# Will this change to a Trainium2 kernel pass its check?

The kernel runs 3 model parts in a row (gptneo, difft, gpt2xl) on the 8 cores of one Trainium2 chip. It is written with Tile and Bass and kept as a source tree under src/, which a build step joins into one file. The check builds it, runs it in the instruction-level simulator with the race detector on, and compares the outputs with a reference. The source before the change passes.

## The change

~~~diff
--- a/src/common/sems.py
+++ b/src/common/sems.py
@@ -6,7 +6,7 @@
     "at_pe", "at_v", "at_x",
     "ex_pe", "ex_v", "ex_a",
     "res", "res_pe", "fin",
-    "cut_pe", "cut_v", "cut_a", "tab_pe", "tab_v",
+    "cut_v", "tab_pe", "tab_v",
     "hc", "rt_v", "ds_pe", "ds_v", "ds_x", "ds_w", "dw_pe", "dw_v", "dm_a", "sg_a",
     "in_v", "in_a", "q_v", "xa_pe", "xa_v", "xa_a", "f_v", "f_a", "f_r",
     "tx0", "tx1", "txh0", "txh1", "txy", "txx",
--- a/src/difft/plan.py
+++ b/src/difft/plan.py
@@ -48,7 +48,8 @@
         *(Load("d_w" + n, getattr(m, "d_w" + n)[:], matrix(k, n), gate) for n in "qkv"), Load("d_wo", m.d_wo[:], matrix(k, "o", E), gate),
     ]
 def gate_loads(k, gate):
-    return [Load("d_gate", k.m.d_gate[:], matrix(k, "mgate"), gate), Load("d_up", k.m.d_up[:], matrix(k, "mup"), gate)]
-def down_load(k, gate):
-    return [Load("d_dn", k.m.d_dn[:], matrix(k, "mdown"), gate)]
+    return [Load("d_gate", k.m.d_gate[:], matrix(k, "mgate"), gate)]
+def ffn_loads(k, gate):
+    gate = [*gate, (k.s.ag_i1, 16)]
+    return [Load("d_up", k.m.d_up[:], matrix(k, "mup"), gate), Load("d_dn", k.m.d_dn[:], matrix(k, "mdown"), gate)]
 
--- a/src/difft/prep.py
+++ b/src/difft/prep.py
@@ -1,22 +1,23 @@
-from src.common.ctx import ACT, ALU, BF16
+from src.common.ctx import ACT, ALU, BF16, G
 from src.common.stream import landed
 from src.difft.config import CUT, E, MIX_GAIN, T
 from src.loads import J
 def cut(k, at, n):
-    m, s, dve = k.m, k.s, k.dve
+    m, s, dve, b = k.m, k.s, k.dve, n % G
     lam = m.lamc[:].rearrange("p (i j) -> p i j", j=2)
     dve.tensor_tensor(out=m.lamp[:], in0=lam[:, :, 0], in1=lam[:, :, 1], op=ALU.mult).then_inc(s.cut_v, 1)
     k.pe.wait_ge(s.cut_v, 1)
-    k.pe.matmul(k.bank[7][:, :2], m.ones[:E, :], m.lamp[:], start=True, stop=True).then_inc(s.cut_pe, 1)
-    k.act.wait_ge(s.cut_pe, 1)
-    k.act.activation(out=m.lame[:], in_=k.bank[7][:, :2], func=ACT.Exp).then_inc(s.cut_a, 1)
-    dve.wait_ge(s.cut_a, 1)
+    k.pe.wait_ge(s.gfree[b], n // G)
+    k.pe.matmul(k.bank[b][:, :2], m.ones[:E, :], m.lamp[:], start=True, stop=True).then_inc(s.gfull[b], 1)
+    k.act.wait_ge(s.gfull[b], n // G + 1)
+    k.act.activation(out=m.lame[:], in_=k.bank[b][:, :2], func=ACT.Exp).then_inc(s.gfree[b], 1)
+    dve.wait_ge(s.gfree[b], n // G + 1)
     dve.memset(m.cutv[:], 1.0).then_inc(s.cut_v, 1)
     dve.wait_ge(s.cut_v, 2)
     dve.scalar_tensor_tensor(
         out=m.cutv[:, 1:2], in0=m.lame[:, 1:2], scalar=-CUT, in1=m.lame[:, 0:1], op0=ALU.add, op1=ALU.subtract
     ).then_inc(s.cut_v, 1)
-    k.pe.wait_ge(s.cut_a, 1)
+    return n + 1
 def tables(k, at, n):
     m, s, pe, dve = k.m, k.s, k.pe, k.dve
     for name in ("cos0", "cos1", "sin0", "sin1"):
--- a/src/gpt2xl/plan.py
+++ b/src/gpt2xl/plan.py
@@ -11,12 +11,12 @@
             t[r, 2 * (A * r + i) + 1, i] = 1
         t[r, :, A] = r == 7
     return t.reshape(8 * 128, 8)
-def matrices(k, keys, qkv, out, up, down):
+def matrices(k, keys, qkv, out):
     arena.row(k, keys, ("x_k", [128, B * 2, 128], BF16))
     arena.row(k, qkv, ("x_wq", [P, C, COLS], BF16), ("x_wk", [P, C, COLS], BF16), ("x_wv", [P, C, COLS], BF16))
     arena.row(k, qkv, ("x_v", [128, B * 2, 128], BF16))
-    arena.row(k, up, ("x_up", [P, C, HID], BF16))
-    arena.row(k, down, ("x_dn", [128, M, D], BF16))
+    arena.row(k, keys, ("x_up", [P, C, HID], BF16))
+    arena.row(k, qkv, ("x_dn", [128, M, D], BF16))
     return arena.row(k, out, ("x_wo", [128, HP, D], BF16), ("yrow", [80, 2048], BF16))
 def work(k, at):
     at = arena.row(k, at, ("xo", [16, 1536], BF16))
@@ -57,9 +57,10 @@
     return cache(k, "k", k.m.x_k[:], gate)
 def value_load(k, gate):
     return cache(k, "v", k.m.x_v[:], gate)
-def up_load(k, gate):
-    return tall("x_up", k.m.x_up[:], rows(k, "up"), gate)
-def down_loads(k, gate):
+def up_load(k):
+    return tall("x_up", k.m.x_up[:], rows(k, "up"), [(k.s.xa_pe, 1)])
+def down_loads(k):
+    gate = [(k.s.xa_pe, 4)]
     down = k.ins["gpt2xl_w_down"]
     return [
         Load("x_dn", k.m.x_dn[:, : M - 1, :], down[: HID - LAST, :].rearrange("(c p) n -> p c n", p=128), gate),
--- a/src/layout.py
+++ b/src/layout.py
@@ -45,7 +45,7 @@
     qkv = dplan.attention(k, front)
     first = qkv + 24576
     ends = [dplan.first(k, first) - up, dplan.gates(k, up) - down, dplan.work(k, down) - end]
-    ends.append(xplan.matrices(k, front, qkv, first, up, gather) - up)
+    ends.append(xplan.matrices(k, front, qkv, first) - up)
     ends.append(xplan.work(k, down + 12800) - end)
     print("layout", end, k.nc.sbuf_usable_end - k.base - end, ends)
     assert max(ends) <= 0
--- a/src/schedule.py
+++ b/src/schedule.py
@@ -54,23 +54,25 @@
         if t == 2:
             for i in range(1, 7):
                 steps.insert(2 * i, (consts.vectors, i))
-            steps += [(consts.settle,), (dprep.cut,)]
+            steps.append((consts.settle,))
         if t == 3:
             steps.insert(3, (own_in.load, 0))
             steps.insert(8, (own_in.load, 1))
         steps = [s for s in steps if len(s) == 1 or s[0] is consts.vectors or 0 <= s[1] < neo.T]
+        if t == 3:
+            steps.insert(10, (exchange.attn_fold, 0))
         if t == 4:
-            steps.insert(0, (exchange.attn_fold, 0))
-            steps.insert(5, (exchange.attn_norm, 0, False))
+            steps = [
+                (qkv.queries, 4), (exchange.attn_norm, 0, False), (qkv.keys, 4), (attn.scores, 3), (qkv.values, 4), (attn.weights, 3), (attn.mix, 3), (oproj.tile, 3)
+            ]
         n = go(k, at, n, *steps)
     return n
 def feed(k, at, n):
     up, down = (lambda g, j: (ffn.up, g, j)), (lambda g, u: (ffn.down, g, u))
     n = go(
-        k, at, n, (attn.scores, 4), (attn.weights, 4), (attn.mix, 4), up(0, 0), (oproj.tile, 4), (load, dplan.attention_loads, ("o", 4)),
-        (load, xplan.qkv_loads, ("o", 4)), up(0, 1), up(0, 2), (exchange.attn_fold, 1), up(0, 3),
-        (exchange.attn_norm, 1, True), down(0, 0), down(0, 1), (exchange.attn_fold, 2), down(0, 2), down(0, 3), (exchange.attn_norm, 2, True),
-        *(down(0, u) for u in range(4, 8)),
+        k, at, n, (attn.scores, 4), (dprep.cut,), up(0, 0), (attn.weights, 4), up(0, 1), (attn.mix, 4), up(0, 2), (oproj.tile, 4),
+        (load, dplan.attention_loads, ("o", 4)), (load, xplan.qkv_loads, ("o", 4)), (exchange.attn_fold, 1), up(0, 3), (exchange.attn_norm, 1, True),
+        down(0, 0), down(0, 1), down(0, 2), (exchange.attn_fold, 2), down(0, 3), down(0, 4), (exchange.attn_norm, 2, True), *(down(0, u) for u in range(5, 8)),
     )
     n = go(
         k, at, n, *(up(1, j) for j in range(4)), (dex.enter_fold, 0), down(1, 0), (dex.enter_norm, 0, True), *(down(1, u) for u in range(1, 4)),
@@ -81,7 +83,7 @@
         k, at, n, (dqkv.heads, 0, q), (dqkv.heads, 0, kk), (dqkv.turn, 0, q), (dqkv.values, 0), (dqkv.turn, 0, kk), up(2, 0), (own.fetch,),
         (dattn.scores, 0), (dattn.weights, 0), up(2, 1), (dattn.turn, 0), up(2, 2), (own.fetch,), (dattn.mix, 0), up(2, 3),
         (load, dplan.gate_loads, ("up", 2)), (dattn.out, 0), down(2, 0), (doproj.tile, 0), (dex.enter_fold, 1), down(2, 1),
-        (dex.enter_norm, 1, True), down(2, 2), down(2, 3), (load, dplan.down_load, ("dn", 2)), (load, xplan.out_load, ("do", 0)),
+        (dex.enter_norm, 1, True), down(2, 2), down(2, 3), (load, dplan.ffn_loads, ("dn", 2)), (load, xplan.out_load, ("do", 0)),
     )
 def difft(k, at, n):
     q, kk = 0, 1
@@ -96,16 +98,13 @@
         k, at, n, (dqkv.heads, 2, q), (dqkv.heads, 2, kk), (dqkv.turn, 2, q), (dqkv.values, 2), (dqkv.turn, 2, kk), (dex.fold_out, 0), (xenter.send,),
         (dattn.scores, 3), (rows.publish, 0, k.m.y0T[:], E["d2"], k.y0s[:, :, :]), (dattn.weights, 3), (dattn.turn, 3), (dattn.mix, 3),
         (dex.attn_fold, 1), (dattn.out, 3), (doproj.tile, 3), (load, xplan.key_load, ("do", 3)), (dex.attn_norm, 1, False), (xenter.norm, False),
-        (xenter.pick,), (xqkv.project,), (load, xplan.value_load, ("xq",)), (dex.attn_fold, 2), (dex.attn_norm, 2, False),
-        *((xkeys.turn, u) for u in range(12)),
+        (xenter.pick,), (xqkv.project,), (load, xplan.value_load, ("xq",)), (dex.attn_fold, 2), (dex.attn_norm, 2, False), *(up(1, c) for c in range(4)),
     )
-    n = go(
-        k, at, n, up(1, 0), (xattn.scores,), up(1, 1), (xattn.softmax,), up(1, 2), up(1, 3), (xattn.mix,), down(1, 0), (xblocks.oproj,),
-        (rows.arrived, 0), down(1, 1), down(1, 2), (xex.attn_out,), *(down(1, u) for u in range(3, 6)), *(up(2, c) for c in range(4)),
-    )
-    end = [(k.s.gfree[at["gu", 2, 3] % G], at["gu", 2, 3] // G + 1)]
+    keys = lambda first: [(xkeys.turn, u) for u in range(first, first + 4)]
     return go(
-        k, at, n, (load, lambda k: xplan.up_load(k, end)), (dex.fold_out, 1), down(2, 0), down(2, 1), down(2, 2), (load, xplan.down_loads, ("gd", 2)),
+        k, at, n, *keys(0), down(1, 0), down(1, 1), *keys(4), down(1, 2), down(1, 3), *keys(8), down(1, 4), (xattn.scores,), (load, xplan.up_load),
+        down(1, 5), (xattn.softmax,), up(2, 0), up(2, 1), (own.fetch,), (xattn.mix,), (load, xplan.down_loads), up(2, 2), (xblocks.oproj,), up(2, 3),
+        (rows.arrived, 0), (dex.fold_out, 1), down(2, 0), (xex.attn_out,), down(2, 1), down(2, 2),
     )
 def gpt2xl(k, at, n):
     go(
~~~

## Review

The diff rewrites src/schedule.py most heavily: dprep.cut moves behind attn.scores 4, own.fetch appears in a new place, and attn_fold 0 moves into t == 3 at index 10. The question is what order front and the start of feed emit, which helper assigns the group number n, and which calls stand beside own_in.load.

~~~text
$ cat -n src/schedule.py | sed -n '1,80p'
1	from src import layout, sections
2	from src.common import consts, own, rows, stream
3	from src.common.ctx import G
4	from src.difft import attn as dattn
5	from src.difft import exchange as dex
6	from src.difft import ffn as dffn
7	from src.difft import oproj as doproj
8	from src.difft import plan as dplan
9	from src.difft import prep as dprep
10	from src.difft import qkv as dqkv
11	from src.gpt2xl import attn as xattn
12	from src.gpt2xl import blocks as xblocks
13	from src.gpt2xl import enter as xenter
14	from src.gpt2xl import exchange as xex
15	from src.gpt2xl import keys as xkeys
16	from src.gpt2xl import plan as xplan
17	from src.gpt2xl import qkv as xqkv
18	from src.gptneo import attn, exchange, ffn, norm_in, oproj, own_in, plan, qkv
19	from src.gptneo import config as neo
20	from src.loads import J
21	from src.order import E
22	def run(k):
23	    layout.take(k)
24	    with sections.section(k):
25	        at = {}
26	        n = front(k, at)
27	        n = feed(k, at, n)
28	        n = difft(k, at, n)
29	        gpt2xl(k, at, n)
30	        sections.finish(k)
31	    sections.store(k)
32	def go(k, at, n, *steps):
33	    for step, *args in steps:
34	        after = step(k, at, n, *args)
35	        n = n if after is None else after
36	    return n
37	def load(k, at, n, make, *slots):
38	    stream.issue(k, J, make(k, *([(k.s.gfull[at[j] % G], at[j] // G + 1)] for j in slots)))
39	def front(k, at):
40	    first, rest = plan.loads(k, consts.loads(k))
41	    stream.issue(k, J, first)
42	    k.pid = k.sp.partition_id()
43	    stream.issue(k, J, rest(dplan.small(k) + xplan.small(k)))
44	    k.act.preload_act_table_set(own.TABLE)
45	    consts.fill(k)
46	    n = go(k, at, 0, (norm_in.stats, 0))
47	    consts.build(k)
48	    n = go(k, at, n, (norm_in.scale, 0), (norm_in.turn, 0, 0), (norm_in.turn, 0, 1))
49	    for t in range(neo.T):
50	        steps = [
51	            (norm_in.stats, t + 1), (qkv.queries, t), (attn.scores, t - 1), (norm_in.scale, t + 1), (qkv.keys, t), (norm_in.turn, t + 1, 0),
52	            (attn.weights, t - 1), (qkv.values, t), (attn.mix, t - 1), (norm_in.turn, t + 1, 1), (oproj.tile, t - 1),
53	        ]
54	        if t == 2:
55	            for i in range(1, 7):
56	                steps.insert(2 * i, (consts.vectors, i))
57	            steps += [(consts.settle,), (dprep.cut,)]
58	        if t == 3:
59	            steps.insert(3, (own_in.load, 0))
60	            steps.insert(8, (own_in.load, 1))
61	        steps = [s for s in steps if len(s) == 1 or s[0] is consts.vectors or 0 <= s[1] < neo.T]
62	        if t == 4:
63	            steps.insert(0, (exchange.attn_fold, 0))
64	            steps.insert(5, (exchange.attn_norm, 0, False))
65	        n = go(k, at, n, *steps)
66	    return n
67	def feed(k, at, n):
68	    up, down = (lambda g, j: (ffn.up, g, j)), (lambda g, u: (ffn.down, g, u))
69	    n = go(
70	        k, at, n, (attn.scores, 4), (attn.weights, 4), (attn.mix, 4), up(0, 0), (oproj.tile, 4), (load, dplan.attention_loads, ("o", 4)),
71	        (load, xplan.qkv_loads, ("o", 4)), up(0, 1), up(0, 2), (exchange.attn_fold, 1), up(0, 3),
72	        (exchange.attn_norm, 1, True), down(0, 0), down(0, 1), (exchange.attn_fold, 2), down(0, 2), down(0, 3), (exchange.attn_norm, 2, True),
73	        *(down(0, u) for u in range(4, 8)),
74	    )
75	    n = go(
76	        k, at, n, *(up(1, j) for j in range(4)), (dex.enter_fold, 0), down(1, 0), (dex.enter_norm, 0, True), *(down(1, u) for u in range(1, 4)),
77	        (dprep.tables,), *(down(1, u) for u in range(4, 8)),
78	    )
79	    q, kk = 0, 1
80	    return go(
~~~

Line 65 runs each list in order, and for t == 3 index 10 places exchange.attn_fold 0 after values 3 and before mix 2 and oproj.tile 2, with own_in.load 0 and 1 ahead of it. The question, from that hunk, is what exchange.attn_fold and attn_norm wait for, read and write.

~~~text
$ cat -n src/gptneo/exchange.py | sed -n '1,60p'
1	from src.common import exchange, own, rows
2	from src.common.ctx import ALU
3	from src.gptneo.config import A, B_DOWN, B_M, C, D, G_M, GROUPS
4	from src.order import E, Q
5	def tokens(g):
6	    return slice(GROUPS[g][0] * A, (GROUPS[g][-1] + 1) * A)
7	def send(k, g, x, n, rx):
8	    rows.complete(k.pool, k, n)
9	    src, read = exchange.buffer(k, x)
10	    t0, nt = GROUPS[g][0], len(GROUPS[g])
11	    exchange.scatter_rows(k, src[:, :nt, :], k.m.recv[:, t0 : t0 + nt, :], rx, read, A)
12	def attn_fold(k, at, n, g):
13	    m, s = k.m, k.s
14	    e, q = E[f"o{g}"], Q[f"o{g}"]
15	    x = m.res[:, :, tokens(g)]
16	    ps = own.fold(k, e, (getattr(s, f"a2a_o{g}"), exchange.SENDERS), [m.recv[:, t, :] for t in GROUPS[g]], m.sel16, 128, C, A)
17	    if e == 0:
18	        k.dve.wait_ge(s.res, 2)
19	    own.add(k, e, x, ps, x)
20	    own.sums(k, e, q, x, 128, C, mean=True)
21	def attn_norm(k, at, n, g, load):
22	    m, s = k.m, k.s
23	    e, q = E[f"o{g}"], Q[f"o{g}"]
24	    x = m.res[:, :, tokens(g)]
25	    w = x.shape[2]
26	    own.rstd(k, e, q, w, 128, D, True, load)
27	    h, sent = own.buffer(k, q)
28	    own.apply(k, e, q, h[:, : C * w].rearrange("p (c t) -> p c t", c=C), x, 128, C, m.vc1[:, G_M : G_M + C], m.vc1[:, B_M : B_M + C], mean=True)
29	    bias = m.vc1[:, B_DOWN : B_DOWN + C].unsqueeze(2).to_broadcast([128, C, w])
30	    k.dve.tensor_tensor(out=x, in0=x, in1=bias, op=ALU.add).then_inc(s.res, 1)
31	    k.pool.wait_ge(s.ex_v, own.DVE * (e + 1))
32	    exchange.gather(k, h[:, : C * w], hT(k, g).rearrange("p r c t -> p r (c t)"), getattr(s, f"ag_h{g}"), sent)
33	def hT(k, g):
34	    return (k.m.hT0, k.m.hT1, k.m.hT2)[g][:]
~~~

attn_fold 0 waits for a2a_o0 through own.fold and for s.res at 2 when e is 0; attn_norm also raises s.res. Line 16 of exchange.py calls own.fold, and own.fetch stands newly in the schedule hunk. The question is which banks, counters and tables src/common/own.py uses for fold, add, sums, rstd, apply and fetch.

~~~text
$ cat -n src/common/own.py | sed -n '1,80p'
1	from src.common.ctx import ACT, ALU, AX
2	PE, DVE, NORM = 2, 10, 3
3	TABLE = "natural_log_exp_and_others"
4	def fetch(k, at, n):
5	    k.act.preload_act_table_set(TABLE)
6	def buffer(k, q):
7	    h, sent = ((k.m.hown0, k.s.txh0), (k.m.hown1, k.s.txh1))[q % 2]
8	    if q >= 2:
9	        k.dve.wait_ge(sent, 16 * (q // 2))
10	    return h, sent
11	def fold(k, e, rx, parts, sel, p, chunks, a, alone=False):
12	    pe, s = k.pe, k.s
13	    pe.wait_ge(*rx)
14	    if e:
15	        pe.wait_ge(s.ex_v, DVE * e - 3)
16	    n = len(parts)
17	    out = k.bank[7][:p, : chunks * n * a].rearrange("p (c t) -> p c t", c=chunks)
18	    for t, rows in enumerate(parts):
19	        for c in range(chunks):
20	            last = pe.matmul(out[:, c, t * a : t * a + a], rows[:, c * p : c * p + p], sel, start=True, stop=True)
21	    last.then_inc(s.ex_pe, PE if alone else 1)
22	    return out
23	def add(k, e, out, psum, res, alone=False):
24	    k.dve.wait_ge(k.s.ex_pe, PE * e + 1)
25	    k.dve.tensor_tensor(out=out, in0=res, in1=psum, op=ALU.add).then_inc(k.s.ex_v, DVE if alone else 1)
26	def sums(k, e, q, x, p, chunks, mean):
27	    s, act, dve, m = k.s, k.act, k.dve, k.m
28	    n = x.shape[2]
29	    sq = m.ex_sq[:p, : chunks * n].rearrange("p (c t) -> p c t", c=chunks)
30	    act.wait_ge(s.ex_v, DVE * e + 1)
31	    act.activation(out=sq, in_=x, func=ACT.Square).then_inc(s.ex_a, 1)
32	    dve.wait_ge(s.ex_v, DVE * e + 1)
33	    if mean:
34	        dve.tensor_reduce(out=m.ex_st[:p, :n], in_=x.rearrange("p c t -> p t c"), axis=AX.X, op=ALU.add)
35	    dve.wait_ge(s.ex_a, NORM * q + 1)
36	    dve.tensor_reduce(out=m.ex_st[:p, n : 2 * n], in_=sq.rearrange("p c t -> p t c"), axis=AX.X, op=ALU.add).then_inc(s.ex_v, 1)
37	def rstd(k, e, q, n, p, width, mean, load):
38	    s, act, dve, pe, m = k.s, k.act, k.dve, k.pe, k.m
39	    pe.wait_ge(s.ex_v, DVE * e + 2)
40	    lo = 0 if mean else n
41	    pe.matmul(k.bank[7][:p, lo : 2 * n], m.ones[:p, :p], m.ex_st[:p, lo : 2 * n], start=True, stop=True).then_inc(s.ex_pe, 1)
42	    if load:
43	        act.preload_act_table_set(TABLE)
44	    if mean:
45	        dve.wait_ge(s.ex_pe, PE * e + 2)
46	        dve.tensor_scalar(out=m.ex_mm[:p, : 2 * n], in0=k.bank[7][:p, : 2 * n], scalar1=1.0 / width, scalar2=None, op0=ALU.mult).then_inc(s.ex_v, 1)
47	        dve.wait_ge(s.ex_v, DVE * e + 3)
48	        dve.tensor_tensor(out=m.ex_var[:p, :n], in0=m.ex_mm[:p, :n], in1=m.ex_mm[:p, :n], op=ALU.mult).then_inc(s.ex_v, 1)
49	        dve.wait_ge(s.ex_v, DVE * e + 4)
50	        dve.tensor_tensor(out=m.ex_var[:p, :n], in0=m.ex_mm[:p, n : 2 * n], in1=m.ex_var[:p, :n], op=ALU.subtract).then_inc(s.ex_v, 1)
51	        act.wait_ge(s.ex_v, DVE * e + 5)
52	        src, scale = m.ex_var[:p, :n], 1.0
53	    else:
54	        act.wait_ge(s.ex_pe, PE * e + 2)
55	        src, scale = k.bank[7][:p, n : 2 * n], 1.0 / width
56	    act.activation(out=m.ex_ln[:p, :n], in_=src, func=ACT.Ln, scale=scale, bias=m.eps[:p, 0:1]).then_inc(s.ex_a, 1)
57	    act.wait_ge(s.ex_a, NORM * q + 2)
58	    act.activation(out=m.ex_rs[:p, :n], in_=m.ex_ln[:p, :n], func=ACT.Exp, scale=-0.5).then_inc(s.ex_a, 1)
59	def apply(k, e, q, h, x, p, chunks, gain, bias=None, mean=False):
60	    s, dve, m = k.s, k.dve, k.m
61	    n = x.shape[2]
62	    shape = [p, chunks, n]
63	    over_c = lambda ap: ap.unsqueeze(1).to_broadcast(shape)
64	    over_t = lambda ap: ap.unsqueeze(2).to_broadcast(shape)
65	    ta = m.ex_ta[:p, : chunks * n].rearrange("p (c t) -> p c t", c=chunks)
66	    tb = m.ex_sq[:p, : chunks * n].rearrange("p (c t) -> p c t", c=chunks)
67	    if mean:
68	        dve.tensor_tensor(out=ta, in0=x, in1=over_c(m.ex_mm[:p, :n]), op=ALU.subtract).then_inc(s.ex_v, 1)
69	        dve.wait_ge(s.ex_v, DVE * e + 6)
70	        dve.wait_ge(s.ex_a, NORM * q + 3)
71	        dve.tensor_tensor(out=tb, in0=ta, in1=over_c(m.ex_rs[:p, :n]), op=ALU.mult).then_inc(s.ex_v, 1)
72	        dve.wait_ge(s.ex_v, DVE * e + 7)
73	        dve.tensor_tensor(out=ta, in0=tb, in1=over_t(gain), op=ALU.mult).then_inc(s.ex_v, 1)
74	        dve.wait_ge(s.ex_v, DVE * e + 8)
75	        dve.tensor_tensor(out=h, in0=ta, in1=over_t(bias), op=ALU.add).then_inc(s.ex_v, 2)
76	    else:
77	        dve.wait_ge(s.ex_a, NORM * q + 3)
78	        dve.tensor_tensor(out=ta, in0=x, in1=over_c(m.ex_rs[:p, :n]), op=ALU.mult).then_inc(s.ex_v, 5)
79	        dve.wait_ge(s.ex_v, DVE * e + 7)
80	        dve.tensor_tensor(out=h, in0=ta, in1=over_t(gain), op=ALU.mult).then_inc(s.ex_v, 3)
~~~

own.fold writes bank 7 with a guard on ex_v for nonzero e alone, rstd reuses bank 7, and fetch preloads an ACT table. exchange.py line 18 waits for s.res at 2, and schedule.py lines 59 and 60 place own_in.load before. The question is what own_in.load does to bank 7, s.res and res, and on which engines.

~~~text
$ cat -n src/gptneo/own_in.py | sed -n '1,30p'
1	from src.common.ctx import ALU, BF16
2	from src.common.stream import landed
3	from src.gptneo.config import A, B_O, C, T
4	from src.loads import J
5	def load(k, at, n, half):
6	    m, s, pe, dve = k.m, k.s, k.pe, k.dve
7	    if half == 0:
8	        for t in range(T):
9	            landed(pe, k, J[f"own{t}"])
10	    else:
11	        pe.wait_ge(s.res, 1)
12	    ps = k.bank[7][:].bitcast(BF16)[:, : 8 * T * A].rearrange("p (c t) -> p c t", c=8)
13	    for j in range(8):
14	        c = half * 8 + j
15	        last = pe.transpose(ps[:, j, :], m.xrow[: T * A, c * 128 : c * 128 + 128], m.identb[: T * A, : T * A])
16	    last.then_inc(s.res_pe, 1)
17	    dve.wait_ge(s.res_pe, half + 1)
18	    bias = m.vc1[:, B_O + half * 8 : B_O + half * 8 + 8].unsqueeze(2).to_broadcast([128, 8, T * A])
19	    dve.tensor_tensor(out=m.res[:, half * 8 : half * 8 + 8, :], in0=ps, in1=bias, op=ALU.add).then_inc(s.res, 1)
~~~

own_in.load 1 writes bank 7 on PE and DVE reads it into m.res, raising s.res to 2; own.fold with e 0 writes bank 7 on PE without a wait for s.res. schedule.py now leaves only qkv.values 3 between them. The question is whether qkv.values makes PE wait for DVE work placed after that read.

~~~text
$ cat -n src/gptneo/qkv.py | sed -n '1,70p'
1	from src.common.ctx import ACT, G
2	from src.common.stream import landed
3	from src.gptneo.config import C, E, H
4	from src.loads import J
5	def heads(k, t, part, n):
6	    m, pe = k.m, k.pe
7	    h = (m.h1_0, m.h1_1)[t % 2]
8	    if t == 0:
9	        landed(pe, k, J[("wq", "wk")[part]])
10	    for hh in range(H):
11	        out = k.bank[n % G][:, (part * H + hh) * 128 : (part * H + hh + 1) * 128]
12	        for c in range(C):
13	            last = pe.matmul(out, (m.wq, m.wk)[part][:, c, hh * E : hh * E + E], h[:, c, :], start=c == 0, stop=c == C - 1)
14	    return last
15	def queries(k, at, n, t):
16	    at["qk", t] = n
17	    s, pe = k.s, k.pe
18	    for j in (at["h", t, 0], at["h", t, 1]):
19	        pe.wait_ge(s.gfree[j % G], j // G + 1)
20	    if n >= G:
21	        pe.wait_ge(s.gfree[n % G], n // G)
22	    heads(k, t, 0, n)
23	    return n + 1
24	def keys(k, at, n, t):
25	    m, s, act = k.m, k.s, k.act
26	    n = at["qk", t]
27	    q = (m.q0, m.q1)[t % 2]
28	    heads(k, t, 1, n).then_inc(s.gfull[n % G], 1)
29	    bank = k.bank[n % G]
30	    if t >= 2:
31	        act.wait_ge(s.at_pe, 3 * (t - 2) + 2)
32	    act.wait_ge(s.gfull[n % G], n // G + 1)
33	    act.activation(out=q[:].rearrange("p h e -> p (h e)"), in_=bank[:, : H * 128], func=ACT.Copy)
34	    act.activation(
35	        out=m.kT[:, :, t * 128 : t * 128 + 128], in_=bank[:, H * 128 :].rearrange("p (h e) -> p h e", h=H), func=ACT.Copy
36	    ).then_inc(s.gfree[n % G], 1)
37	def values(k, at, n, t):
38	    at["v", t] = n
39	    m, s, pe, dve = k.m, k.s, k.pe, k.dve
40	    h = (m.h1_0, m.h1_1)[t % 2]
41	    b = n % G
42	    if t == 0:
43	        landed(pe, k, J["wv"])
44	    if n >= G:
45	        pe.wait_ge(s.gfree[b], n // G)
46	    for c in range(C):
47	        last = pe.matmul(k.bank[b][:, : H * E], h[:, c, :], m.wv[:, c, :], start=c == 0, stop=c == C - 1)
48	    last.then_inc(s.gfull[b], 1)
49	    dve.wait_ge(s.gfull[b], n // G + 1)
50	    dve.tensor_copy(out=m.v[:, t, :], in_=k.bank[b][:, : H * E]).then_inc(s.gfree[b], 1)
51	    return n + 1
~~~

At t = 3, qkv.values makes PE wait for gfree at n // G alone, the release of an earlier group, so those lines show no wait on DVE work after own_in.load 1. The question, from exchange.py line 16, is which tiles GROUPS puts in o0, where that send is placed, and who waits for s.res or touches bank 7.

~~~text
$ grep -rnE 'GROUPS|^G =|\bT = |T, |s\.res\b|bank\[7\]|s\.cut_|gfree\[|exchange\.send|\bsend\(' src/gptneo
src/gptneo/own_in.py:11:        pe.wait_ge(s.res, 1)
src/gptneo/own_in.py:12:    ps = k.bank[7][:].bitcast(BF16)[:, : 8 * T * A].rearrange("p (c t) -> p c t", c=8)
src/gptneo/own_in.py:19:    dve.tensor_tensor(out=m.res[:, half * 8 : half * 8 + 8, :], in0=ps, in1=bias, op=ALU.add).then_inc(s.res, 1)
src/gptneo/config.py:2:T, D, C = 5, 2048, 16
src/gptneo/config.py:7:GROUPS = ((0, 1), (2, 3), (4,))
src/gptneo/norm_in.py:1:from src.common.ctx import ACT, ALU, BF16, G
src/gptneo/norm_in.py:35:        pe.wait_ge(s.gfree[b], n // G)
src/gptneo/norm_in.py:53:    last.then_inc(s.gfree[b], 1)
src/gptneo/attn.py:1:from src.common.ctx import ACT, ALU, AX, BF16, G
src/gptneo/attn.py:12:    pe.wait_ge(s.gfree[nq % G], nq // G + 1)
src/gptneo/attn.py:62:    pe.wait_ge(s.gfree[nv % G], nv // G + 1)
src/gptneo/attn.py:63:    pe.wait_ge(s.gfree[b], n // G)
src/gptneo/attn.py:74:    act.activation(out=out[:].rearrange("p h e -> p (h e)"), in_=k.bank[b][:, : H * 128], func=ACT.Copy).then_inc(s.gfree[b], 1)
src/gptneo/plan.py:5:from src.gptneo.config import A, C, D, E, H, M, T, VECS
src/gptneo/plan.py:12:        ("q0", [128, H, 128], BF16), ("q1", [128, H, 128], BF16), ("kT", [128, H, T * 128], BF16), ("v", [128, T, H * E], BF16),
src/gptneo/ffn.py:2:from src.common.ctx import ACT, G
src/gptneo/ffn.py:4:from src.gptneo.config import A, B_UP, C, GROUPS, M
src/gptneo/ffn.py:5:from src.gptneo.exchange import hT, send
src/gptneo/ffn.py:12:    nt = len(GROUPS[g])
src/gptneo/ffn.py:20:    pe.wait_ge(s.gfree[b], n // G)
src/gptneo/ffn.py:37:    last.then_inc(s.gfree[b], 1)
src/gptneo/ffn.py:47:        pe.wait_ge(s.gfree[nup % G], nup // G + 1)
src/gptneo/ffn.py:51:    pe.wait_ge(s.gfree[b], n // G)
src/gptneo/ffn.py:57:    if u == 4 * len(GROUPS[g]) - 1:
src/gptneo/ffn.py:58:        send(k, g, E[f"d{g}"], n, getattr(s, f"a2a_d{g}"))
src/gptneo/exchange.py:3:from src.gptneo.config import A, B_DOWN, B_M, C, D, G_M, GROUPS
src/gptneo/exchange.py:6:    return slice(GROUPS[g][0] * A, (GROUPS[g][-1] + 1) * A)
src/gptneo/exchange.py:7:def send(k, g, x, n, rx):
src/gptneo/exchange.py:10:    t0, nt = GROUPS[g][0], len(GROUPS[g])
src/gptneo/exchange.py:16:    ps = own.fold(k, e, (getattr(s, f"a2a_o{g}"), exchange.SENDERS), [m.recv[:, t, :] for t in GROUPS[g]], m.sel16, 128, C, A)
src/gptneo/exchange.py:18:        k.dve.wait_ge(s.res, 2)
src/gptneo/exchange.py:30:    k.dve.tensor_tensor(out=x, in0=x, in1=bias, op=ALU.add).then_inc(s.res, 1)
src/gptneo/qkv.py:1:from src.common.ctx import ACT, G
src/gptneo/qkv.py:19:        pe.wait_ge(s.gfree[j % G], j // G + 1)
src/gptneo/qkv.py:21:        pe.wait_ge(s.gfree[n % G], n // G)
src/gptneo/qkv.py:36:    ).then_inc(s.gfree[n % G], 1)
src/gptneo/qkv.py:45:        pe.wait_ge(s.gfree[b], n // G)
src/gptneo/qkv.py:50:    dve.tensor_copy(out=m.v[:, t, :], in_=k.bank[b][:, : H * E]).then_inc(s.gfree[b], 1)
src/gptneo/out.py:2:from src.gptneo.config import A, C, GROUPS
src/gptneo/out.py:9:    ps = own.fold(k, e, (getattr(s, f"a2a_d{g}"), exchange.SENDERS), [m.recv[:, t, :] for t in GROUPS[g]], m.sel16, 128, C, A)
(47 lines in all)
~~~

config.py line 7 puts tiles 0 and 1 in o0, so fold 0 does not need oproj.tile 2; the printed lines do not show where the o0 send sits. Hazards open: bank 7 between own_in.load 1 and fold 0, cut in a shared bank, moved x_up and x_dn bytes, ffn_loads gate, ACT table. The question is what oproj.tile waits for and when it sends.

~~~text
$ cat -n src/gptneo/oproj.py | sed -n '1,50p'
1	from src.common import exchange, rows
2	from src.common.ctx import G
3	from src.common.stream import landed
4	from src.gptneo.config import GROUP_OF, GROUPS, H
5	from src.gptneo.exchange import send
6	from src.loads import J
7	from src.order import E
8	def tile(k, at, n, t):
9	    m, s, pe = k.m, k.s, k.pe
10	    g, nmix = GROUP_OF[t], at["mix", t]
11	    part = exchange.buffer(k, E[f"o{g}"])[0][:, t - GROUPS[g][0], :]
12	    after = exchange.free(k, E[f"o{g}"])
13	    mix = (m.mix0, m.mix1)[t % 2]
14	    pe.wait_ge(s.gfree[nmix % G], nmix // G + 1)
15	    if t == 0:
16	        landed(pe, k, J["wo"])
17	    for cb in range(4):
18	        b = (n + cb) % G
19	        pe.wait_ge(s.gfree[b], (n + cb) // G)
20	        for hh in range(H):
21	            last = pe.matmul(k.bank[b][:], mix[:, hh, :], m.wo[:, hh, cb * 512 : cb * 512 + 512], start=hh == 0, stop=hh == H - 1)
22	        last.then_inc(s.gfull[b], 1)
23	        rows.evacuate(k, n + cb, part[:, cb * 512 : cb * 512 + 512], 512, after)
24	    at["o", t] = n + 3
25	    if t == GROUPS[g][-1]:
26	        send(k, g, E[f"o{g}"], n + 3, getattr(s, f"a2a_o{g}"))
27	    return n + 4
~~~

oproj.tile sends o0 after tile 1, so in t == 2, ahead of own_in.load; a2a_o0 therefore cannot stand for the bank 7 read. Those lines show waits on the mix release and on older banks. The question, from the old place of fold 0 behind mix 2 and oproj.tile 2, is whether attn.py's PE waits covered DVE there.

~~~text
$ cat -n src/gptneo/attn.py | sed -n '1,76p'
1	from src.common.ctx import ACT, ALU, AX, BF16, G
2	from src.gptneo.config import E, H, SCALE
3	def span(t):
4	    first = max(0, t - 2)
5	    return first, t - first + 1
6	def scores(k, at, n, t):
7	    nq = at["qk", t]
8	    m, s, pe, act, dve = k.m, k.s, k.pe, k.act, k.dve
9	    q = (m.q0, m.q1)[t % 2]
10	    first, nk = span(t)
11	    w = nk * 128
12	    pe.wait_ge(s.gfree[nq % G], nq // G + 1)
13	    pe.wait_ge(s.at_x, 2 * t)
14	    for hh in range(H):
15	        out = k.bank[4 + hh]
16	        pe.matmul(out[:, :w], q[:, hh, :], m.kT[:, hh, first * 128 : first * 128 + w], start=True, stop=False)
17	        if nk == 3:
18	            pe.matmul(out[:, :128], m.identb[:], m.maskf[:], start=False, stop=False)
19	        pe.matmul(out[:, w - 128 : w], m.identb[:], m.maskd[:], start=False, stop=True).then_inc(s.at_pe, 1)
20	    for hh in range(H):
21	        dve.wait_ge(s.at_pe, 3 * t + 1 + hh)
22	        dve.reduce_max(out=m.mx[:, hh : hh + 1], in_=k.bank[4 + hh][:, :w], axis=AX.X).then_inc(s.at_v, 1)
23	    dve.wait_ge(s.at_v, 7 * t + 2)
24	    dve.wait_ge(s.at_x, 2 * t)
25	    dve.tensor_scalar(out=m.nm[:], in0=m.mx[:], scalar1=-SCALE, scalar2=None, op0=ALU.mult).then_inc(s.at_v, 1)
26	    act.wait_ge(s.at_v, 7 * t + 3)
27	    for hh in range(H):
28	        act.activation(
29	            out=m.p[:, hh, :w], in_=k.bank[4 + hh][:, :w], func=ACT.Exp, scale=SCALE, bias=m.nm[:, hh : hh + 1], accum_out=m.rs[:, hh : hh + 1]
30	        ).then_inc(s.at_x, 1)
31	def weights(k, at, n, t):
32	    m, s, pe, dve = k.m, k.s, k.pe, k.dve
33	    nk = span(t)[1]
34	    dve.wait_ge(s.at_x, 2 * t + 2)
35	    dve.reciprocal(out=m.ri[:], in_=m.rs[:]).then_inc(s.at_v, 1)
36	    dve.wait_ge(s.at_v, 7 * t + 4)
37	    for hh in range(H):
38	        p = m.p[:, hh, : nk * 128]
39	        dve.tensor_scalar(out=p, in0=p, scalar1=m.ri[:, hh : hh + 1], scalar2=None, op0=ALU.mult).then_inc(s.at_v, 1)
40	    pe.wait_ge(s.at_v, 7 * t + 6)
41	    pT = k.bank[6][:].bitcast(BF16)
42	    for hh in range(H):
43	        for j in range(nk):
44	            col = (hh * 3 + j) * 128
45	            last = pe.transpose(pT[:, col : col + 128], m.p[:, hh, j * 128 : j * 128 + 128], m.identb[:])
46	    last.then_inc(s.at_pe, 1)
47	    dve.wait_ge(s.at_pe, 3 * t + 3)
48	    if t:
49	        mix_1 = at["mix", t - 1]
50	        dve.wait_ge(s.gfull[mix_1 % G], mix_1 // G + 1)
51	    dve.tensor_copy(
52	        out=m.pT[:, :, :nk, :], in_=pT[:, : H * 384].rearrange("p (h j q) -> p h j q", h=H, j=3)[:, :, :nk, :]
53	    ).then_inc(s.at_v, 1)
54	def mix(k, at, n, t):
55	    at["mix", t] = n
56	    nv = at["v", t]
57	    m, s, pe, act = k.m, k.s, k.pe, k.act
58	    out = (m.mix0, m.mix1)[t % 2]
59	    first, nk = span(t)
60	    b = n % G
61	    pe.wait_ge(s.at_v, 7 * t + 7)
62	    pe.wait_ge(s.gfree[nv % G], nv // G + 1)
63	    pe.wait_ge(s.gfree[b], n // G)
64	    for hh in range(H):
65	        for j in range(nk):
66	            last = pe.matmul(
67	                k.bank[b][:, hh * 128 : hh * 128 + 128], m.v[:, first + j, hh * E : hh * E + E], m.pT[:, hh, j, :], start=j == 0, stop=j == nk - 1
68	            )
69	    last.then_inc(s.gfull[b], 1)
70	    act.wait_ge(s.gfull[b], n // G + 1)
71	    if t >= 2:
72	        no_2 = at["o", t - 2]
73	        act.wait_ge(s.gfull[no_2 % G], no_2 // G + 1)
74	    act.activation(out=out[:].rearrange("p h e -> p (h e)"), in_=k.bank[b][:, : H * 128], func=ACT.Copy).then_inc(s.gfree[b], 1)
75	    return n + 1
~~~

With four banks in rotation, old oproj.tile 2 would wait for the values 3 release on DVE, behind the res add; fold 0 now precedes it. attn.py uses banks 4 to 6, but G itself is unread. The question is what G is, whether o0 has e equal to 0, and how bank 7 is made.

~~~text
$ grep -rnE '^ *G\b.*=|\bG, |\bG = |^E\b|^Q\b|ORDER|"o0"|o\{g\}|SENDERS =|bank ?=|\bbank\b.*psum|alloc_psum|gfree =|cut\b' src
src/gptneo/norm_in.py:36:    bank = k.bank[b][:].bitcast(BF16)
src/gptneo/exchange.py:14:    e, q = E[f"o{g}"], Q[f"o{g}"]
src/gptneo/exchange.py:16:    ps = own.fold(k, e, (getattr(s, f"a2a_o{g}"), exchange.SENDERS), [m.recv[:, t, :] for t in GROUPS[g]], m.sel16, 128, C, A)
src/gptneo/exchange.py:23:    e, q = E[f"o{g}"], Q[f"o{g}"]
src/gptneo/qkv.py:29:    bank = k.bank[n % G]
src/gptneo/oproj.py:11:    part = exchange.buffer(k, E[f"o{g}"])[0][:, t - GROUPS[g][0], :]
src/gptneo/oproj.py:12:    after = exchange.free(k, E[f"o{g}"])
src/gptneo/oproj.py:26:        send(k, g, E[f"o{g}"], n + 3, getattr(s, f"a2a_o{g}"))
src/schedule.py:57:            steps += [(consts.settle,), (dprep.cut,)]
src/common/ctx.py:9:G = 4
src/common/arena.py:15:    k.bank = [k.nc.alloc_psum_tensor(f"bank{b}", [128, 512], F32) for b in range(8)]
src/common/rows.py:25:        bank = k.bank[b][:].bitcast(BF16)
src/common/sems.py:27:    k.s.gfree = [k.tc.alloc_semaphore(f"gfree{b}") for b in range(G)]
src/order.py:1:ROWS = ("o0", "o1", "o2", "d0", "d1", "p0", "d2", "e0", "p1", "p2", "x0", "e1", "e2", "x1")
src/order.py:2:E = {name: i for i, name in enumerate(ROWS)}
src/order.py:3:Q = {name: i for i, name in enumerate(r for r in ROWS if r[0] != "e" and r != "x1")}
src/difft/attn.py:92:    bank = k.bank[b][:].bitcast(BF16)
src/difft/ffn.py:14:    b, sg = n % G, (m.sg0, m.sg1)[c2 % 2]
src/difft/qkv.py:14:    b, qb = n % G, single(k, "qb", g)
src/difft/qkv.py:38:    b, hc = n % G, single(k, "hc", g)
src/difft/qkv.py:63:    b, r = nh % G, n % G
src/difft/prep.py:5:def cut(k, at, n):
src/loads.py:1:ORDER = (
src/loads.py:10:J = {name: j for j, name in enumerate(ORDER)}
src/gpt2xl/keys.py:13:    bank = k.bank[b][:].bitcast(BF16)
~~~

The open point on bank 7 rests on how the simulator judges PSUM accesses, which no printed line has shown. The question is where lib/concourse holds the race detector.

~~~text
$ grep -rnE 'race_detect|RaceDetect|race detector|detect_race|vector clock|happens.before' lib/concourse
(library or docs, not printed)
~~~

G is 4 and o0 has e 0, so fold 0 waits for a2a_o0 alone, and bank 7 is a raw PSUM allocation. The lib search pointed to lib/concourse/race_detector.pyi, class RaceDetector from line 112. The question is whether that class orders accesses by semaphore clocks and tracks PSUM writes after reads.

~~~text
$ cat -n lib/concourse/race_detector.pyi | sed -n '108,186p'
(library or docs, not printed)
~~~

The lines read show engine clocks, semaphore updates and RaceCondition; that the detector tracks PSUM is likely, not shown there. The bank 7 overwrite stays unguarded. The question, from the feed hunk that moves up(0, 1) and up(0, 2) before oproj.tile 4, is whether ffn.up waits on something issued later, giving a cycle first.

~~~text
$ cat -n src/gptneo/ffn.py | sed -n '1,60p'
1	from src.common import exchange, rows
2	from src.common.ctx import ACT, G
3	from src.common.stream import landed
4	from src.gptneo.config import A, B_UP, C, GROUPS, M
5	from src.gptneo.exchange import hT, send
6	from src.loads import J
7	from src.order import E
8	UP = M // 2
9	def up(k, at, n, g, j):
10	    m, s, pe, act = k.m, k.s, k.pe, k.act
11	    h = hT(k, g)
12	    nt = len(GROUPS[g])
13	    w = nt * 128
14	    b = n % G
15	    if j == 0:
16	        pe.wait_ge(getattr(s, f"ag_h{g}"), 16)
17	    if g == 0 and j == 0:
18	        landed(pe, k, J["up0"])
19	        landed(pe, k, J["up1"])
20	    pe.wait_ge(s.gfree[b], n // G)
21	    for i in range(2):
22	        col = (2 * j + i) * 128
23	        out = k.bank[b][:, i * w : i * w + w].rearrange("p (r t) -> p r t", r=8)
24	        for c in range(C):
25	            last = pe.matmul(out, m.up[:, c, col : col + 128], h[:, :, c, :], start=c == 0, stop=c == C - 1)
26	    last.then_inc(s.gfull[b], 1)
27	    if j == 0 and g:
28	        act.wait_ge(s.gfull[at["dn", g - 1] % G], at["dn", g - 1] // G + 1)
29	    act.wait_ge(s.gfull[b], n // G + 1)
30	    for i in range(2):
31	        c = 2 * j + i
32	        last = act.activation(
33	            out=m.hid[:, c, :nt, :].rearrange("p t (r a) -> p r t a", a=A),
34	            in_=k.bank[b][:, i * w : i * w + w].rearrange("p (r t a) -> p r t a", r=8, t=nt),
35	            func=ACT.Gelu_apprx_tanh, bias=m.vc1[:, B_UP + c : B_UP + c + 1],
36	        )
37	    last.then_inc(s.gfree[b], 1)
38	    at["up", g] = n
39	    return n + 1
40	def down(k, at, n, g, u):
41	    m, s, pe = k.m, k.s, k.pe
42	    i, cb = u // 4, u % 4
43	    nup = at["up", g]
44	    part, after = exchange.buffer(k, E[f"d{g}"])[0], exchange.free(k, E[f"d{g}"])
45	    b = n % G
46	    if i == 0 and cb == 0:
47	        pe.wait_ge(s.gfree[nup % G], nup // G + 1)
48	        if g == 0:
49	            landed(pe, k, J["dn0"])
50	            landed(pe, k, J["dn1"])
51	    pe.wait_ge(s.gfree[b], n // G)
52	    for c in range(M):
53	        last = pe.matmul(k.bank[b][:], m.hid[:, c, i, :], m.dn[:, c, cb * 512 : cb * 512 + 512], start=c == 0, stop=c == M - 1)
54	    last.then_inc(s.gfull[b], 1)
55	    rows.evacuate(k, n, part[:, i, cb * 512 : cb * 512 + 512], 512, after)
56	    at["dn", g] = n
57	    if u == 4 * len(GROUPS[g]) - 1:
58	        send(k, g, E[f"d{g}"], n, getattr(s, f"a2a_d{g}"))
59	    return n + 1
~~~

On PE, ffn.up(0, 0) waits for ag_h0, up0, up1 and a bank release in the lines read; up(0, 1) and up(0, 2) wait there for a bank release, so no cycle shows there, though the gates of up0 and up1 were not read. Bank 7 remains unguarded. What does the check on the changed kernel report?

## Verdict

1. schedule.py moves exchange.attn_fold 0 from the head of t == 4 to index 10 of t == 3: own_in.load 1, values 3, attn_fold 0, mix 2, turn, oproj.tile 2.
2. own_in.py 12-19: load 1 transposes into bank 7 on PE; DVE then reads bank 7 and raises s.res to 2. own.py 11-20: fold 0 writes bank 7 on PE. order.py gives o0 e = 0, so line 15 is skipped and PE waits for a2a_o0 alone. The wait for s.res at 2 (exchange.py 18) is on DVE.
3. Before: oproj.tile 2 stood between. G is 4, so one of its banks is likely that of values 3, and oproj.py 19 then waits for the DVE copy (qkv.py 50) behind the res add.
4. Now: values 3 waits for an earlier release (qkv.py 45), and o0 was sent after tile 1 in t == 2 (config.py 7, oproj.py 25-26). Nothing orders PE's write after DVE's read: a data race on bank 7. That the detector tracks PSUM is likely, not read.
5. ffn.py 15-20 shows no cycle for the earlier ups. attn_fold 0 needs tiles 0 and 1, sent before.
6. Open, unread: x_up and x_dn over the attention bytes with xa_pe gates, ffn_loads with ag_i1, cut in a rotating bank, the ACT tables. They weigh less than step 4.

Forecast: data race.

## The check

~~~text
tile_stack_gptneo_difft_gpt2xl.py: 40 modules, 1717 lines
E   concourse.bass_interp.WorkerRaceCondition: Worker process crashed during simulation: 1 (exit code 1), 4 (exit code 1), 7 (exit code 1)
E   Worker 1 raised bass_rust.PsumBankConflict: PSUM bank conflict (core 0): PE WRITE(bank7) and the earlier DVE READ(bank7) both use PSUM bank 7, partitions 0-31, and nothing orders them: the earlier instruction is DVE instruction #105 and engine PE is only synchronized with DVE instructions through #103. Two engines may not access one 2048-byte PSUM bank within the same 32-partition quadrant at the same time, reads included and whether or not their bytes overlap (here partitions 0-127 on DVE and 0-127 on PE): the bank is one single-ported RAM per partition and the hardware does not arbitrate. On trn2 the NEFF runs to completion and NRT reports TRAINIUM_NC_ERROR_TYPE_PSUM_COLLISION (NRT_EXEC_COMPLETED_WITH_ERR, code 1004), a colliding read can return corrupted data and a colliding Activation or DVE write is mostly dropped; measured for every pairing of a PE write, an Activation read or write and a DVE read or write in one block, clean across quadrants and across banks. Order the two with a semaphore wait, or put them on different banks. (neuron-cc's scheduler fences such pairs, in a
E   Prior Instruction I-1169 : DVE TensorTensor wait:S[res_pe]>=2 out=[dt.float32@timed_kernel/res_120_set+640:[[1280, 128], [1, 640]]] in=[dt.bfloat16@bank7_set:[[1024, 128], [1, 640]], dt.float32@timed_kernel/vc1_99_set+40:[[104, 128], [1, 8], [0, 80]]] op=AluOpType.add  update:S[res]++1 layer=timed_kernel
E   Current Instruction I-1190 :  PE Matmult wait:S[a2a_o0]>=16 out=[dt.float32@bank7_set:[[512, 128], [1, 16]]] in=[dt.bfloat16@timed_kernel/cb_94_set+384:[[810, 128], [1, 16]], dt.bfloat16@timed_kernel/recv_132_set:[[10240, 128], [1, 128]]] start_tensor_calc=True stop_tensor_calc=True tile_size=(128, 128) tile_position=(0, 0)  layer=timed_kernel
E   Prior READ AP: PhysicalAccessPattern(ap=[[1024, 128], [1, 640]], offset=0, dtype=dt.bfloat16, dynamic_ap_info=None, memref='bank7', memsetref='bank7_set', shape_register=None, bass_ap=None)
E   Current WRITE AP: PhysicalAccessPattern(ap=[[512, 128], [1, 16]], offset=0, dtype=dt.float32, dynamic_ap_info=None, memref='bank7', memsetref='bank7_set', shape_register=None, bass_ap=None)
E   Prior Instruction Traceback:
E     File "test_sim_stack_gptneo_difft_gpt2xl.py", line 1161, in test_tile_stack_gptneo_difft_gpt2xl
E       _rtest()
E     File "test_sim_stack_gptneo_difft_gpt2xl.py", line 867, in test_tile_stack_gptneo_difft_gpt2xl
E       _ret = tile_stack_gptneo_difft_gpt2xl_kernel(tc, ins, outs)
E     File "src/main.py:9, in tile_stack_gptneo_difft_gpt2xl_kernel
E       schedule__run(common_ctx__Ctx(tc, ins, outs))
E     File "src/schedule.py:26, in schedule__run
E       n = schedule__front(k, at)
E     File "src/schedule.py:68, in schedule__front
E       n = schedule__go(k, at, n, *steps)
E     File "src/schedule.py:34, in schedule__go
E       after = step(k, at, n, *args)
E     File "src/gptneo/own_in.py:19, in gptneo_own_in__load
E       dve.tensor_tensor(out=m.res[:, half * 8 : half * 8 + 8, :], in0=ps, in1=bias, op=common_ctx__ALU.add).then_inc(s.res, 1)
E   Current Instruction Traceback:
E     File "test_sim_stack_gptneo_difft_gpt2xl.py", line 1161, in test_tile_stack_gptneo_difft_gpt2xl
E       _rtest()
E     File "test_sim_stack_gptneo_difft_gpt2xl.py", line 867, in test_tile_stack_gptneo_difft_gpt2xl
E       _ret = tile_stack_gptneo_difft_gpt2xl_kernel(tc, ins, outs)
E     File "src/main.py:9, in tile_stack_gptneo_difft_gpt2xl_kernel
E       schedule__run(common_ctx__Ctx(tc, ins, outs))
E     File "src/schedule.py:26, in schedule__run
E       n = schedule__front(k, at)
E     File "src/schedule.py:68, in schedule__front
E       n = schedule__go(k, at, n, *steps)
E     File "src/schedule.py:34, in schedule__go
E       after = step(k, at, n, *args)
E     File "src/gptneo/exchange.py:16, in gptneo_exchange__attn_fold
E       ps = common_own__fold(k, e, (getattr(s, f"a2a_o{g}"), common_exchange__SENDERS), [m.recv[:, t, :] for t in gptneo_config__GROUPS[g]], m.sel16, 128, gptneo_config__C, gptneo_config__A)
E     File "src/common/own.py:20, in common_own__fold
E       last = pe.matmul(out[:, c, t * a : t * a + a], rows[:, c * p : c * p + p], sel, start=True, stop=True)
E   (The other workers' errors are in this exception's `raised`, and on stderr.)
1 failed
~~~

## Finding the cause

The check answered that PE's fold write into bank 7 is unordered with DVE's res add from own_in.py line 19. The bytes moved by the diff remain open. The question is where src/layout.py places front and qkv, where x_up and x_dn now start, and first, up and down.

~~~text
$ cat -n src/layout.py | sed -n '1,60p'
1	from src.common import arena, consts, sems
2	from src.common.ctx import BF16, F32
3	from src.difft import config as dif
4	from src.difft import plan as dplan
5	from src.gpt2xl import config as xl
6	from src.gpt2xl import plan as xplan
7	from src.gptneo import config as neo
8	from src.gptneo import plan as nplan
9	def take(k):
10	    sems.take(k)
11	    place(k)
12	    arena.banks(k)
13	    consts.views(k)
14	def place(k):
15	    k.base = (k.nc.sbuf_usable_end - k.nc.sbuf_bytes_remaining + 31) // 32 * 32
16	    part = arena.row(
17	        k, 0,
18	        ("cb", [128, consts.COLS], BF16), ("ident", [128, 128], F32), ("hsel", [128, 2], F32), ("ones", [128, 128], F32), ("eps", [128, 1], F32),
19	        ("vc1", [128, neo.VECS], F32), ("vc2", [128, dif.VECS], F32), ("vc3", [xl.P, xl.VECS], F32), ("vc4", [128, xl.VECS4], F32), ("vc5", [xl.LAST, 1], F32),
20	        ("lamc", [dif.E, 4], F32), ("lamp", [dif.E, 2], F32), ("lame", [128, 2], F32), ("cutv", [128, 2], F32),
21	        ("x_core", [128, 8], F32), ("selown", [128, xl.A], BF16), ("x3", [128, xl.D], BF16),
22	        ("ex_sq", [128, 512], F32), ("ex_ta", [128, 512], F32), ("ex_st", [128, 64], F32), ("ex_mm", [128, 64], F32),
23	        ("ex_var", [128, 32], F32), ("ex_ln", [128, 32], F32), ("ex_rs", [128, 32], F32), ("hown0", [128, 512], BF16), ("hown1", [128, 512], BF16),
24	        ("res", [128, neo.C, neo.T * neo.A], F32), ("y0T", [128, neo.C, neo.T * neo.A], BF16),
25	    )
26	    recv = arena.row(k, part, ("part0", [128, 2, 2048], BF16), ("part1", [128, 2, 2048], BF16))
27	    arena.row(k, part, ("cst", [128, consts.COLS], F32), ("vrow0", [32, 128], BF16))
28	    arena.row(
29	        k, recv + 16384,
30	        ("vrow1", [neo.VECS - 32, 128], BF16), ("vrow2", [dif.VECS, 128], BF16), ("lamr", [4, dif.E], BF16),
31	        ("vrow3", [xl.VECS, xl.P], BF16), ("vrow4", [xl.VECS4, 128], BF16), ("vrow5", [1, xl.LAST], BF16),
32	    )
33	    gather = arena.row(k, recv, ("recv", [128, 5, 2048], BF16))
34	    arena.row(k, recv + 1024, ("d_recv", [128, 5, dif.D], BF16))
35	    arena.row(k, recv + 16384, ("x_recv", [xl.B, xl.D], BF16))
36	    front = arena.row(
37	        k, gather, ("hT0", [128, 8, 16, 32], BF16), ("hT1", [128, 8, 16, 32], BF16), ("hT2", [128, 8, 16, 16], BF16), ("hid", [128, 8, 2, 128], BF16)
38	    )
39	    arena.row(k, gather + 12288, ("xrow", [80, 2048], BF16))
40	    arena.row(k, gather + 4096, ("d_h0", [128, 8, 12, 16], BF16))
41	    arena.row(k, gather + 8192, ("d_h1", [128, 8, 12, 32], BF16))
42	    arena.row(k, gather + 16384, ("d_h2", [128, 8, 12, 16], BF16))
43	    up = nplan.front(k, front)
44	    down, end = nplan.ffn(k, up, up + 32768)
45	    qkv = dplan.attention(k, front)
46	    first = qkv + 24576
47	    ends = [dplan.first(k, first) - up, dplan.gates(k, up) - down, dplan.work(k, down) - end]
48	    ends.append(xplan.matrices(k, front, qkv, first) - up)
49	    ends.append(xplan.work(k, down + 12800) - end)
50	    print("layout", end, k.nc.sbuf_usable_end - k.base - end, ends)
51	    assert max(ends) <= 0
~~~

The open point concerns the gates xa_pe at 1 and 4 that the diff gives to x_up and x_dn. The question is what else src/gpt2xl/plan.py lays in these rows.

~~~text
$ cat -n src/gpt2xl/plan.py | sed -n '1,75p'
1	import numpy as np
2	from concourse import bass
3	from src.common import arena
4	from src.common.ctx import BF16, F32
5	from src.common.stream import Load
6	from src.gpt2xl.config import A, B, C, COLS, D, E, H, HID, HP, LAST, M, P, STEP, VECS4
7	def core_table():
8	    t = np.zeros((8, 128, 8), np.float32)
9	    for r in range(8):
10	        for i in range(A):
11	            t[r, 2 * (A * r + i) + 1, i] = 1
12	        t[r, :, A] = r == 7
13	    return t.reshape(8 * 128, 8)
14	def matrices(k, keys, qkv, out):
15	    arena.row(k, keys, ("x_k", [128, B * 2, 128], BF16))
16	    arena.row(k, qkv, ("x_wq", [P, C, COLS], BF16), ("x_wk", [P, C, COLS], BF16), ("x_wv", [P, C, COLS], BF16))
17	    arena.row(k, qkv, ("x_v", [128, B * 2, 128], BF16))
18	    arena.row(k, keys, ("x_up", [P, C, HID], BF16))
19	    arena.row(k, qkv, ("x_dn", [128, M, D], BF16))
20	    return arena.row(k, out, ("x_wo", [128, HP, D], BF16), ("yrow", [80, 2048], BF16))
21	def work(k, at):
22	    at = arena.row(k, at, ("xo", [16, 1536], BF16))
23	    arena.row(k, at, ("ptd", [128, B, 4, H], BF16))
24	    return arena.row(
25	        k, at,
26	        ("x_ta", [128, 8, B], F32), ("x3n", [128, D], BF16), ("x_h", [P, C, B], BF16), ("x_bn", [128, 4, 6], F32), ("x_mv", [128, 2], F32),
27	        ("x_ln", [128, 1], F32), ("x_rs", [128, 1], F32), ("x_own", [P, C, A], F32), ("x_qkv", [128, 6, B], F32),
28	        ("qd", [128, B, H, 2], BF16), ("kd", [128, HP, B], F32), ("x_s", [128, 4, B], F32), ("x_p", [B, 4, H, 32], BF16),
29	        ("x_psx", [B, H, E], BF16), ("x_x", [128, H, B], BF16), ("x_mx", [B, H], F32), ("x_m2", [B, H], F32), ("x_nm", [B, H], F32),
30	        ("x_r", [B, H], F32), ("x_t", [B, H], F32), ("x_es", [B, H], F32), ("x_den", [B, H], F32), ("x_ri", [B, H], F32),
31	        ("x_psf", [B, H], F32), ("x_tv", [128, HP * B], F32), ("x_mix", [128, HP, B], BF16), ("x_h2", [P, 8, C, A], BF16),
32	        ("x_pre", [128, M, B], F32), ("x_hid", [128, M, B], BF16), ("y2T", [P, C, A], BF16),
33	    )
34	def small(k):
35	    i, m = k.ins, k.m
36	    vec = lambda v: i["gpt2xl_" + v]
37	    own = lambda v: vec(v)[bass.ds(k.pid * STEP, COLS)].rearrange("(c p) -> c p", p=128)
38	    return [
39	        Load("x_core", m.x_core[:], k.nc.inline_tensor(core_table(), name="core_table")[bass.ds(k.pid * 128, 128), :]),
40	        *(Load("x_" + v, m.vrow3[j * C : j * C + C, :], vec(v).rearrange("(c p) -> c p", p=P)) for j, v in enumerate(("g_a", "b_a", "b_o", "g_m", "b_m", "b_down"))),
41	        *(Load("x_" + v, m.vrow4[2 * j : 2 * j + 2, :], own(v)) for j, v in enumerate(("b_q", "b_k", "b_v"))),
42	        Load("x_b_up", m.vrow4[6:VECS4, :], vec("b_up")[: HID - LAST].rearrange("(c p) -> c p", p=128)),
43	        Load("x_b_last", m.vrow5[:], vec("b_up")[HID - LAST :].rearrange("(c p) -> c p", c=1)),
44	    ]
45	def cache(k, name, dst, gate):
46	    src = k.ins[f"gpt2xl_{name}_past"][:, bass.ds(k.pid * 3, H), :, :].rearrange("b h (t u) e -> (h t) b (u e)", u=4)
47	    return [Load(f"x_{name}", dst.rearrange("p (b u) e -> p b (u e)", u=2), src, gate)]
48	def tall(name, dst, src, gate):
49	    return [Load(name, dst[:96], src[:96], gate), Load(name + "_4", dst[96:], src[96:], gate)]
50	def rows(k, name):
51	    return k.ins["gpt2xl_w_" + name].rearrange("(c p) n -> p c n", p=P)
52	def qkv_loads(k, gate):
53	    return [ld for n in "qkv" for ld in tall("x_w" + n, getattr(k.m, "x_w" + n)[:], rows(k, n)[:, :, bass.ds(k.pid * STEP, COLS)], gate)]
54	def out_load(k, gate):
55	    return [Load("x_wo", k.m.x_wo[:], k.ins["gpt2xl_w_o"][bass.ds(k.pid * STEP, COLS), :].rearrange("(c p) n -> p c n", p=128), gate)]
56	def key_load(k, gate):
57	    return cache(k, "k", k.m.x_k[:], gate)
58	def value_load(k, gate):
59	    return cache(k, "v", k.m.x_v[:], gate)
60	def up_load(k):
61	    return tall("x_up", k.m.x_up[:], rows(k, "up"), [(k.s.xa_pe, 1)])
62	def down_loads(k):
63	    gate = [(k.s.xa_pe, 4)]
64	    down = k.ins["gpt2xl_w_down"]
65	    return [
66	        Load("x_dn", k.m.x_dn[:, : M - 1, :], down[: HID - LAST, :].rearrange("(c p) n -> p c n", p=128), gate),
67	        Load("x_dl", k.m.x_dn[:LAST, M - 1, :], down[HID - LAST :, :], gate),
68	    ]
~~~

The gates xa_pe at 1 and 4 need their increments. The question, from xattn.scores, softmax and mix in the schedule hunk, is which PE instructions of src/gpt2xl/attn.py raise xa_pe and which tensors they read last.

~~~text
$ cat -n src/gpt2xl/attn.py | sed -n '1,75p'
1	from src.common.ctx import ACT, ALU, AX, BF16, G
2	from src.common.stream import landed
3	from src.gpt2xl.config import B, E, H, HP, S, SCALE
4	from src.gpt2xl.keys import SLOTS
5	from src.loads import J
6	def heads(k, h):
7	    return k.act.copy if h < 2 else k.dve.tensor_copy
8	def scores(k, at, n):
9	    m, s, pe, dve = k.m, k.s, k.pe, k.dve
10	    dve.wait_ge(s.in_v, 6)
11	    dve.memset(m.ptd[:], 0.0).then_inc(s.xa_v, 1)
12	    pe.wait_ge(s.q_v, 6)
13	    for u in (at["keys", SLOTS - 2], at["keys", SLOTS - 1]):
14	        pe.wait_ge(s.gfree[u % G], u // G + 1)
15	    for sp in range(2):
16	        for b in range(B):
17	            last = pe.matmul(k.bank[4 + sp][:, b * 8 : b * 8 + 8], m.x_k[:, b * 2 + sp, :], m.qd[:, b, :, :], start=True, stop=True)
18	    last.then_inc(s.xa_pe, 1)
19	    for eng in (k.act, dve):
20	        eng.wait_ge(s.xa_pe, 1)
21	    for h in range(H):
22	        q = slice(32 * h, 32 * h + 32)
23	        for sp in range(2):
24	            src = k.bank[4 + sp][q, : B * 8].rearrange("p (b h u) -> p h u b", h=H, u=2)[:, h]
25	            last = heads(k, h)(out=m.x_s[q, 2 * sp : 2 * sp + 2, :], in_=src)
26	        if h % 2:
27	            last.then_inc((s.xa_a, s.xa_v)[h // 2], 1)
28	    pe.wait_ge(s.xa_v, 2)
29	    pe.wait_ge(s.xa_a, 1)
30	    for u in range(4):
31	        pe.transpose(k.bank[6][:B, u * S : u * S + S], m.x_s[:, u, :], m.ident[:])
32	    for hp in range(HP):
33	        last = pe.matmul(k.bank[4][:B, hp * 2 : hp * 2 + 2], m.kd[:, hp, :], m.hsel[:], start=True, stop=True)
34	    last.then_inc(s.xa_pe, 1)
35	def softmax(k, at, n):
36	    m, s, act, dve = k.m, k.s, k.act, k.dve
37	    past = k.bank[6][:B, :].rearrange("b (u h t) -> b h u t", u=4, h=H)
38	    me = k.bank[4][:B, :H]
39	    dve.wait_ge(s.xa_pe, 2)
40	    dve.tensor_reduce(out=m.x_mx[:], in_=past, axis=AX.XY, op=ALU.max).then_inc(s.xa_v, 1)
41	    dve.wait_ge(s.xa_v, 3)
42	    dve.tensor_tensor(out=m.x_m2[:], in0=m.x_mx[:], in1=me, op=ALU.max).then_inc(s.xa_v, 1)
43	    dve.wait_ge(s.xa_v, 4)
44	    dve.tensor_scalar(out=m.x_nm[:], in0=m.x_m2[:], scalar1=-SCALE, scalar2=None, op0=ALU.mult).then_inc(s.xa_v, 1)
45	    dve.wait_ge(s.xa_v, 5)
46	    dve.scalar_tensor_tensor(out=m.x_t[:], in0=me, scalar=SCALE, in1=m.x_nm[:], op0=ALU.mult, op1=ALU.add).then_inc(s.xa_v, 1)
47	    act.wait_ge(s.xa_v, 5)
48	    for h in range(H):
49	        last = act.activation(
50	            out=m.x_p[:, :, h, :], in_=past[:, h], func=ACT.Exp, scale=SCALE, bias=m.x_nm[:, h : h + 1], accum_out=m.x_r[:, h : h + 1]
51	        )
52	    last.then_inc(s.xa_a, 1)
53	    act.wait_ge(s.xa_v, 6)
54	    act.activation(out=m.x_es[:], in_=m.x_t[:], func=ACT.Exp).then_inc(s.xa_a, 1)
55	    dve.wait_ge(s.xa_a, 3)
56	    dve.tensor_tensor(out=m.x_den[:], in0=m.x_r[:], in1=m.x_es[:], op=ALU.add).then_inc(s.xa_v, 1)
57	    dve.wait_ge(s.xa_v, 7)
58	    dve.reciprocal(out=m.x_ri[:], in_=m.x_den[:]).then_inc(s.xa_v, 1)
59	    dve.wait_ge(s.xa_v, 8)
60	    ri = m.x_ri[:].unsqueeze(1).unsqueeze(3).to_broadcast([B, 4, H, 32])
61	    dve.tensor_tensor(out=m.x_p[:], in0=m.x_p[:], in1=ri, op=ALU.mult).then_inc(s.xa_v, 1)
62	    dve.tensor_tensor(out=m.x_psf[:], in0=m.x_es[:], in1=m.x_ri[:], op=ALU.mult).then_inc(s.xa_v, 1)
63	    dve.wait_ge(s.xa_v, 10)
64	    dve.tensor_copy(out=m.x_psx[:], in_=m.x_psf[:].unsqueeze(2).to_broadcast([B, H, E])).then_inc(s.xa_v, 1)
65	def mix(k, at, n):
66	    m, s, pe, act, dve = k.m, k.s, k.pe, k.act, k.dve
67	    pT = k.bank[5][:].bitcast(BF16)
68	    pe.wait_ge(s.xa_v, 9)
69	    for u in range(4):
70	        pe.transpose(pT[:, u * B : u * B + B], m.x_p[:, u].rearrange("b h t -> b (h t)"), m.identb[:B, :B])
71	    pe.wait_ge(s.xa_v, 11)
72	    for hp in range(HP):
73	        last = pe.transpose(pT[:, (4 + hp) * B : (5 + hp) * B], m.x_psx[:, 2 * hp : 2 * hp + 2, :].rearrange("b h e -> b (h e)"), m.identb[:B, :B])
74	    last.then_inc(s.xa_pe, 1)
75	    for eng in (act, dve):
~~~

The diff moves d_up into ffn_loads with a gate on ag_i1, and d_gate stays. The question is where src/difft/plan.py places mgate, mup, mdown and the attention tensors.

~~~text
$ cat -n src/difft/plan.py | sed -n '1,60p'
1	from src.common import arena
2	from src.common.ctx import BF16, F32
3	from src.common.stream import Load
4	from src.difft.config import C, D, E, H, M, T, V
5	def attention(k, at):
6	    return arena.row(
7	        k, at,
8	        ("d_wq", [128, C, H * E], BF16), ("d_wk", [128, C, H * E], BF16), ("d_wv", [128, C, V], BF16), ("d_wo", [E, H, D], BF16),
9	        ("cs", [E, 2, T * 128], BF16), ("d_k", [E, H, T * 128], BF16), ("d_v", [128, T, V], BF16),
10	        ("ghb", [128, V], F32), ("csr", [128, 2, T, 2, 48], BF16), ("ghr", [128, V], BF16),
11	    )
12	def first(k, at):
13	    return arena.row(
14	        k, at,
15	        ("hc_0", [128, C, 1, 128], BF16), ("d_q_0", [E, H, 128], BF16), ("qb_0", [E, 2, H, 128], BF16), ("rt1_0", [E, 256], F32), ("rt2_0", [E, 256], F32),
16	        ("d_p_0", [128, H, 128], BF16), ("d_pT_0", [128, 1, 128], BF16), ("d_sq_0", [128, V], BF16), ("d_mix_0", [128, V], BF16), ("d_mixT_0", [E, H, 128], BF16),
17	        ("d_st_0", [128, 16], F32),
18	    )
19	def gates(k, at):
20	    return arena.row(
21	        k, at,
22	        ("d_gate", [128, C, M * 128], BF16), ("d_up", [128, C, M * 128], BF16), ("sg0", [128, 256], F32), ("sg1", [128, 256], F32),
23	        ("y1T", [128, C, T * 16], BF16), ("rt1_1", [E, 512], F32), ("rt2_1", [E, 512], F32),
24	    )
25	def work(k, at):
26	    return arena.row(
27	        k, at,
28	        ("d_dn", [128, M, D], BF16), ("hc_1", [128, C, 2, 128], BF16), ("d_q_1", [E, H, T * 128], BF16), ("qb_1", [E, 2, H, 256], BF16),
29	        ("d_p_1", [128, H, 512], BF16), ("d_p_2", [128, H, 512], BF16), ("d_pT_1", [128, T, 128], BF16), ("d_sq_1", [128, V], BF16),
30	        ("d_mix_1", [128, V], BF16), ("d_mix_2", [128, V], BF16), ("d_mixT_1", [E, H, 128], BF16), ("d_mixT_2", [E, H, 128], BF16),
31	        ("d_st_1", [128, 16], F32), ("d_st_2", [128, 16], F32),
32	    )
33	def single(k, name, i):
34	    return getattr(k.m, f"{name}_{min(i, 1)}")
35	def double(k, name, i):
36	    return getattr(k.m, f"{name}_{2 - i % 2 if i else 0}")
37	def small(k):
38	    i, m = k.ins, k.m
39	    row = lambda name, at: Load("d_" + name, m.vrow2[at : at + C, :], i["difft_" + name].rearrange("(c p) -> c p", p=128))
40	    return [row("g_a", 0), row("g_m", C), Load("lam", m.lamr[:], i["difft_lam"][:, :])]
41	def matrix(k, name, p=128):
42	    return k.ins["difft_w_" + name].rearrange("(c p) n -> p c n", p=p)
43	def attention_loads(k, gate):
44	    i, m = k.ins, k.m
45	    turn = lambda name, j, half: Load(f"{name}{half}", m.csr[:, j, :, half, :], i["difft_" + name].rearrange("(t p) f -> p t f", p=128), gate)
46	    return [
47	        turn("cos", 0, 0), turn("cos", 0, 1), turn("sin", 1, 0), turn("sin", 1, 1), Load("g_h", m.ghr[:], i["difft_g_h"][:].partition_broadcast(128), gate),
48	        *(Load("d_w" + n, getattr(m, "d_w" + n)[:], matrix(k, n), gate) for n in "qkv"), Load("d_wo", m.d_wo[:], matrix(k, "o", E), gate),
49	    ]
50	def gate_loads(k, gate):
51	    return [Load("d_gate", k.m.d_gate[:], matrix(k, "mgate"), gate)]
52	def ffn_loads(k, gate):
53	    gate = [*gate, (k.s.ag_i1, 16)]
54	    return [Load("d_up", k.m.d_up[:], matrix(k, "mup"), gate), Load("d_dn", k.m.d_dn[:], matrix(k, "mdown"), gate)]
~~~

xa_pe reaches 1 after the last read of x_k in xattn.scores line 18, 2 at line 34 and 3 at line 74, so the x_up gate follows those reads. The question is whether the fourth increment in src/gpt2xl/attn.py follows mix's reads of x_v, which x_dn now overlays at qkv.

~~~text
$ cat -n src/gpt2xl/attn.py | sed -n '74,115p'
74	    last.then_inc(s.xa_pe, 1)
75	    for eng in (act, dve):
76	        eng.wait_ge(s.xa_pe, 3)
77	    for h in range(H):
78	        q = slice(32 * h, 32 * h + 32)
79	        last = heads(k, h)(out=m.ptd[q, :, :, h].rearrange("p b u -> p u b"), in_=pT[q, : 4 * B].rearrange("p (u b) -> p u b", u=4))
80	        if h % 2:
81	            last.then_inc((s.xa_a, s.xa_v)[h // 2], 1)
82	    dve.wait_ge(s.xa_a, 4)
83	    dve.tensor_tensor(
84	        out=m.x_tv[:], in0=pT[:, 4 * B : 6 * B], in1=m.x_qkv[:, 2 * HP :, :].rearrange("p g b -> p (g b)"), op=ALU.mult
85	    ).then_inc(s.xa_v, 1)
86	    landed(pe, k, J["x_v"])
87	    pe.wait_ge(s.xa_a, 4)
88	    pe.wait_ge(s.xa_v, 12)
89	    for b in range(B):
90	        for sp in range(2):
91	            rhs = m.ptd[:, b, 2 * sp : 2 * sp + 2, :]
92	            last = pe.matmul(k.bank[4][:, b * 8 : b * 8 + 8], m.x_v[:, b * 2 + sp, :], rhs, start=sp == 0, stop=sp == 1)
93	    last.then_inc(s.xa_pe, 1)
94	    for half, (eng, copy, sem) in enumerate(((act, act.copy, s.xa_a), (dve, dve.tensor_copy, s.xa_v))):
95	        q = slice(E * half, E * half + E)
96	        eng.wait_ge(s.xa_pe, 4)
97	        copy(out=m.x_x[q, :, :], in_=k.bank[4][q, : B * 8].rearrange("p (b u h) -> p u h b", u=2, h=H)[:, half]).then_inc(sem, 1)
98	    pe.wait_ge(s.xa_a, 5)
99	    pe.wait_ge(s.xa_v, 14)
100	    for half in range(2):
101	        last = pe.matmul(k.bank[6][:, : HP * B], m.sumsel[half], m.x_x[:, half::2, :], start=half == 0, stop=half == 1)
102	    last.then_inc(s.xa_pe, 1)
103	    dve.wait_ge(s.xa_pe, 5)
104	    dve.tensor_tensor(out=m.x_mix[:].rearrange("p g b -> p (g b)"), in0=k.bank[6][:, : HP * B], in1=m.x_tv[:], op=ALU.add).then_inc(s.xa_v, 1)
105	    dve.wait_ge(s.xa_v, 15)
106	    dve.tensor_scalar(
107	        out=m.x_mix[E:, HP - 1, :], in0=m.x_mix[E:, HP - 1, :], scalar1=m.x_core[E:, 6:7], scalar2=None, op0=ALU.mult
108	    ).then_inc(s.xa_v, 1)
~~~

Every reader of the removed counters and of s.res matters, since the patch will add a PE wait on s.res. The question is who names cut_pe, cut_a, cut_v, s.res, ag_i1 or bank 7 in src.

~~~text
$ grep -rnE 'cut_(pe|a|v)|s\.res\b|ag_i|bank\[7\]|down_load\b|x_dn|x_up' src
src/gptneo/own_in.py:11:        pe.wait_ge(s.res, 1)
src/gptneo/own_in.py:12:    ps = k.bank[7][:].bitcast(BF16)[:, : 8 * T * A].rearrange("p (c t) -> p c t", c=8)
src/gptneo/own_in.py:19:    dve.tensor_tensor(out=m.res[:, half * 8 : half * 8 + 8, :], in0=ps, in1=bias, op=ALU.add).then_inc(s.res, 1)
src/gptneo/exchange.py:18:        k.dve.wait_ge(s.res, 2)
src/gptneo/exchange.py:30:    k.dve.tensor_tensor(out=x, in0=x, in1=bias, op=ALU.add).then_inc(s.res, 1)
src/gptneo/out.py:10:    k.dve.wait_ge(s.res, 3 + g)
src/common/consts.py:67:    ps = k.bank[7][:].bitcast(BF16)[:width, :n]
src/common/own.py:17:    out = k.bank[7][:p, : chunks * n * a].rearrange("p (c t) -> p c t", c=chunks)
src/common/own.py:41:    pe.matmul(k.bank[7][:p, lo : 2 * n], m.ones[:p, :p], m.ex_st[:p, lo : 2 * n], start=True, stop=True).then_inc(s.ex_pe, 1)
src/common/own.py:46:        dve.tensor_scalar(out=m.ex_mm[:p, : 2 * n], in0=k.bank[7][:p, : 2 * n], scalar1=1.0 / width, scalar2=None, op0=ALU.mult).then_inc(s.ex_v, 1)
src/common/own.py:55:        src, scale = k.bank[7][:p, n : 2 * n], 1.0 / width
src/common/sems.py:9:    "cut_v", "tab_pe", "tab_v",
src/common/sems.py:17:    "ag_i0", "ag_i1", "ag_i2", "a2a_p0", "a2a_p1", "a2a_p2", "ag_f0", "ag_f1", "ag_f2", "a2a_e0", "a2a_e1", "a2a_e2",
src/difft/plan.py:53:    gate = [*gate, (k.s.ag_i1, 16)]
src/difft/exchange.py:27:    normed(k, g, f"d{g}", k.m.y0T[:, :C, tokens(g)], G_A, getattr(k.s, f"ag_i{g}"), load)
src/difft/qkv.py:15:    pe.wait_ge(getattr(s, f"ag_i{g}"), 16)
src/difft/qkv.py:39:    pool.wait_ge(getattr(s, f"ag_i{g}"), 16)
src/difft/prep.py:8:    dve.tensor_tensor(out=m.lamp[:], in0=lam[:, :, 0], in1=lam[:, :, 1], op=ALU.mult).then_inc(s.cut_v, 1)
src/difft/prep.py:9:    k.pe.wait_ge(s.cut_v, 1)
src/difft/prep.py:15:    dve.memset(m.cutv[:], 1.0).then_inc(s.cut_v, 1)
src/difft/prep.py:16:    dve.wait_ge(s.cut_v, 2)
src/difft/prep.py:19:    ).then_inc(s.cut_v, 1)
src/loads.py:8:    "x_wo", "x_k", "x_v", "x_up", "x_up_4", "x_dn", "x_dl",
src/gpt2xl/plan.py:18:    arena.row(k, keys, ("x_up", [P, C, HID], BF16))
src/gpt2xl/plan.py:19:    arena.row(k, qkv, ("x_dn", [128, M, D], BF16))
src/gpt2xl/plan.py:61:    return tall("x_up", k.m.x_up[:], rows(k, "up"), [(k.s.xa_pe, 1)])
src/gpt2xl/plan.py:66:        Load("x_dn", k.m.x_dn[:, : M - 1, :], down[: HID - LAST, :].rearrange("(c p) n -> p c n", p=128), gate),
src/gpt2xl/plan.py:67:        Load("x_dl", k.m.x_dn[:LAST, M - 1, :], down[HID - LAST :, :], gate),
src/gpt2xl/blocks.py:30:    landed(pe, k, J["x_up"])
src/gpt2xl/blocks.py:31:    landed(pe, k, J["x_up_4"])
src/gpt2xl/blocks.py:37:            last = pe.matmul(out, m.x_up[:, c, c2 * 128 : c2 * 128 + w], m.x_h2[:, :, c, :], start=c == 0, stop=c == C - 1)
src/gpt2xl/blocks.py:55:    for name in ("x_dn", "x_dl"):
src/gpt2xl/blocks.py:59:    return partial(k, n, [m.x_hid[:h, c, :] for c, h in enumerate(height)], [m.x_dn[:h, c, :] for c, h in enumerate(height)], E["x1"], k.s.a2a_x1)
~~~

The fourth increment of xa_pe, line 93, follows every x_v matmul of lines 89 to 92, so the x_dn gate covers x_v. s.res reaches 2 with own_in.load 1; attn_norm raises it later. Does the kernel pass once PE waits for s.res at 2 before fold 0 writes bank 7?

The message names a PE write to bank 7, from own.py line 20 with a wait for a2a_o0 at 16, against the earlier DVE read of bank 7 in own_in.py line 19, which raises s.res to 2. The change inserts attn_fold 0 at index 10 of t == 3, so only values 3 stands between. With G at 4, values 3 waits for the release of a group before own_in.load 1, and own.py line 14 skips the ex_v wait because e is 0. Previously oproj.tile 2 ran first and reused the bank of values 3, whose DVE copy follows the res add. The wait for s.res at 2 in exchange.py line 18 holds DVE, not PE, so PE knows DVE up to instruction 103 while the read is 105.

~~~diff
--- a/src/gptneo/exchange.py
+++ b/src/gptneo/exchange.py
@@ -13,6 +13,8 @@
     m, s = k.m, k.s
     e, q = E[f"o{g}"], Q[f"o{g}"]
     x = m.res[:, :, tokens(g)]
+    if e == 0:
+        k.pe.wait_ge(s.res, 2)
     ps = own.fold(k, e, (getattr(s, f"a2a_o{g}"), exchange.SENDERS), [m.recv[:, t, :] for t in GROUPS[g]], m.sel16, 128, C, A)
     if e == 0:
         k.dve.wait_ge(s.res, 2)
~~~

PE now holds fold 0 until DVE has read bank 7 for the second half of res, so the bank 7 conflict should go and the early fold stays. The kernel likely passes; what remains less sure is the reuse of the difft attention bytes by x_up.

~~~text
tile_stack_gptneo_difft_gpt2xl.py: 40 modules, 1719 lines
E   concourse.bass_interp.DeadlockException: Deadlock detected!
Core 1 deadlocked waiting for Sem109 (ex_v), sem=100 is_ge 110 in I-4545
Core 1 deadlocked waiting for Sem175 (gfull2), sem=39 is_ge 40 in I-4495
Core 1 deadlocked waiting for Sem108 (ex_pe), sem=20 is_ge 23 in I-4485
Core 1 deadlocked waiting for Sem143 (y1), sem=0 is_ge 1 in I-4853
Core 1 deadlocked waiting for Sem109 (ex_v), sem=100 is_ge 107 in I-4461
(cores stuck: [0, 1, 2, 3, 4, 5, 6, 7]; every core's waits and its program are in check.log)
1 failed
~~~

The check answered no: the race is gone, but PE waits for ex_v at 107, which is 10 * 11 - 3, the fold of e1 at place 11 of ROWS, while ex_v stands at 100. The change puts dex.fold_out 1 before xex.attn_out. The question is how src/common/exchange.py uses those places.

~~~text
$ cat -n src/common/exchange.py | sed -n '1,70p'
1	SENDERS, READ = 16, 16
2	def buffer(k, x):
3	    return ((k.m.part0, k.s.tx0), (k.m.part1, k.s.tx1))[x % 2]
4	def free(k, x):
5	    return [(buffer(k, x)[1], READ * (x // 2))] if x >= 2 else []
6	def scatter_rows(k, src, dst, rx, read, a):
7	    free = "t d" if len(src.shape) == 3 else "d"
8	    k.pool.remote_dma_broadcast_einops(dst, src, rx, read, rearrange=f"R (S a) {free} -> S (R a) {free}", sizes={"a": a, "S": 8})
9	def gather(k, src, dst, rx, read):
10	    k.pool.remote_dma_broadcast_einops(dst, src, rx, read, repeat="R p f -> S p R f")
11	def gather_rows(k, src, dst, rx, read):
12	    k.pool.remote_dma_broadcast_einops(dst, src, rx, read, repeat="R p f -> S R p f")
~~~

The same ex_v wait rests on E, taken from ROWS in src/order.py, where x0 stands at 10 and e1 at 11. The question is which lines of src use E and Q or a literal place for e1, x0 or their neighbours, so that swapping the two can be judged.

~~~text
$ grep -rnE 'E\[|Q\[|ROWS|ex_v,|ex_pe,|tx0|tx1|txx|txy|a2a_e|a2a_x0' src
src/gptneo/ffn.py:44:    part, after = exchange.buffer(k, E[f"d{g}"])[0], exchange.free(k, E[f"d{g}"])
src/gptneo/ffn.py:58:        send(k, g, E[f"d{g}"], n, getattr(s, f"a2a_d{g}"))
src/gptneo/exchange.py:14:    e, q = E[f"o{g}"], Q[f"o{g}"]
src/gptneo/exchange.py:25:    e, q = E[f"o{g}"], Q[f"o{g}"]
src/gptneo/exchange.py:33:    k.pool.wait_ge(s.ex_v, own.DVE * (e + 1))
src/gptneo/out.py:7:    e = E[f"d{g}"]
src/gptneo/oproj.py:11:    part = exchange.buffer(k, E[f"o{g}"])[0][:, t - GROUPS[g][0], :]
src/gptneo/oproj.py:12:    after = exchange.free(k, E[f"o{g}"])
src/gptneo/oproj.py:26:        send(k, g, E[f"o{g}"], n + 3, getattr(s, f"a2a_o{g}"))
src/sections.py:13:    for sem, uses in ((s.tx0, 7), (s.tx1, 7), (s.txh0, 5), (s.txh1, 5), (s.txy, 3), (s.txx, 1)):
src/schedule.py:99:        (dattn.scores, 3), (rows.publish, 0, k.m.y0T[:], E["d2"], k.y0s[:, :, :]), (dattn.weights, 3), (dattn.turn, 3), (dattn.mix, 3),
src/schedule.py:111:        k, at, n, (xblocks.up,), (dex.fold_out, 2), (rows.publish, 1, k.m.y1T[:], E["e2"], k.y1s[:, :, :]), (xblocks.down,), (rows.arrived, 1),
src/schedule.py:112:        (xex.fold_out,), (rows.publish, 2, k.m.y2T[:], E["x1"], k.y2s[:, :, :]), (rows.arrived, 2),
src/common/rows.py:40:    n = turn(k, n, yT, (k.s.ex_v, 10 * (e + 1)), k.m.yrow[:], [(k.s.txy, exchange.READ * i)] if i else [])
src/common/rows.py:42:    exchange.gather_rows(k, k.m.yrow[:tok, : chunks * p], dst, getattr(k.s, f"rx_y{i}"), k.s.txy)
src/common/own.py:15:        pe.wait_ge(s.ex_v, DVE * e - 3)
src/common/own.py:21:    last.then_inc(s.ex_pe, PE if alone else 1)
src/common/own.py:24:    k.dve.wait_ge(k.s.ex_pe, PE * e + 1)
src/common/own.py:25:    k.dve.tensor_tensor(out=out, in0=res, in1=psum, op=ALU.add).then_inc(k.s.ex_v, DVE if alone else 1)
src/common/own.py:30:    act.wait_ge(s.ex_v, DVE * e + 1)
src/common/own.py:32:    dve.wait_ge(s.ex_v, DVE * e + 1)
src/common/own.py:36:    dve.tensor_reduce(out=m.ex_st[:p, n : 2 * n], in_=sq.rearrange("p c t -> p t c"), axis=AX.X, op=ALU.add).then_inc(s.ex_v, 1)
src/common/own.py:39:    pe.wait_ge(s.ex_v, DVE * e + 2)
src/common/own.py:41:    pe.matmul(k.bank[7][:p, lo : 2 * n], m.ones[:p, :p], m.ex_st[:p, lo : 2 * n], start=True, stop=True).then_inc(s.ex_pe, 1)
src/common/own.py:45:        dve.wait_ge(s.ex_pe, PE * e + 2)
src/common/own.py:46:        dve.tensor_scalar(out=m.ex_mm[:p, : 2 * n], in0=k.bank[7][:p, : 2 * n], scalar1=1.0 / width, scalar2=None, op0=ALU.mult).then_inc(s.ex_v, 1)
src/common/own.py:47:        dve.wait_ge(s.ex_v, DVE * e + 3)
src/common/own.py:48:        dve.tensor_tensor(out=m.ex_var[:p, :n], in0=m.ex_mm[:p, :n], in1=m.ex_mm[:p, :n], op=ALU.mult).then_inc(s.ex_v, 1)
src/common/own.py:49:        dve.wait_ge(s.ex_v, DVE * e + 4)
src/common/own.py:50:        dve.tensor_tensor(out=m.ex_var[:p, :n], in0=m.ex_mm[:p, n : 2 * n], in1=m.ex_var[:p, :n], op=ALU.subtract).then_inc(s.ex_v, 1)
src/common/own.py:51:        act.wait_ge(s.ex_v, DVE * e + 5)
src/common/own.py:54:        act.wait_ge(s.ex_pe, PE * e + 2)
src/common/own.py:68:        dve.tensor_tensor(out=ta, in0=x, in1=over_c(m.ex_mm[:p, :n]), op=ALU.subtract).then_inc(s.ex_v, 1)
src/common/own.py:69:        dve.wait_ge(s.ex_v, DVE * e + 6)
src/common/own.py:71:        dve.tensor_tensor(out=tb, in0=ta, in1=over_c(m.ex_rs[:p, :n]), op=ALU.mult).then_inc(s.ex_v, 1)
src/common/own.py:72:        dve.wait_ge(s.ex_v, DVE * e + 7)
src/common/own.py:73:        dve.tensor_tensor(out=ta, in0=tb, in1=over_t(gain), op=ALU.mult).then_inc(s.ex_v, 1)
src/common/own.py:74:        dve.wait_ge(s.ex_v, DVE * e + 8)
src/common/own.py:75:        dve.tensor_tensor(out=h, in0=ta, in1=over_t(bias), op=ALU.add).then_inc(s.ex_v, 2)
src/common/own.py:78:        dve.tensor_tensor(out=ta, in0=x, in1=over_c(m.ex_rs[:p, :n]), op=ALU.mult).then_inc(s.ex_v, 5)
(69 lines in all)
~~~

The stuck list also names gfull2 at 40, y1 at 1, ex_pe at 23 and ex_v at 110. The question, from xex.attn_out in the schedule hunk, is which waits src/gpt2xl/exchange.py places on PE, DVE and Pool around x0.

~~~text
$ cat -n src/gpt2xl/exchange.py | sed -n '1,60p'
1	from src.common import exchange, own
2	from src.common.ctx import ALU
3	from src.gpt2xl.config import A, B_DOWN, B_M, C, D, G_M, P
4	from src.order import E, Q
5	def attn_out(k, at, n):
6	    m, s = k.m, k.s
7	    e, q, x = E["x0"], Q["x0"], m.x_own[:]
8	    ps = own.fold(k, e, (s.a2a_x0, exchange.SENDERS), [m.x_recv[:]], m.sel6, P, C, A)
9	    own.add(k, e, x, ps, x)
10	    own.sums(k, e, q, x, P, C, mean=True)
11	    own.rstd(k, e, q, A, P, D, True, False)
12	    h, sent = own.buffer(k, q)
13	    own.apply(k, e, q, h[:P, : C * A].rearrange("p (c t) -> p c t", c=C), x, P, C, m.vc3[:, G_M : G_M + C], m.vc3[:, B_M : B_M + C], mean=True)
14	    bias = m.vc3[:, B_DOWN : B_DOWN + C].unsqueeze(2).to_broadcast([P, C, A])
15	    k.dve.tensor_tensor(out=x, in0=x, in1=bias, op=ALU.add).then_inc(s.f_r, 1)
16	    k.pool.wait_ge(s.ex_v, own.DVE * (e + 1))
17	    exchange.gather(k, h[:P, : C * A], m.x_h2[:].rearrange("p r c t -> p r (c t)"), s.ag_g, sent)
18	def fold_out(k, at, n):
19	    m, s = k.m, k.s
20	    e = E["x1"]
21	    ps = own.fold(k, e, (s.a2a_x1, exchange.SENDERS), [m.x_recv[:]], m.sel6, P, C, A, alone=True)
22	    k.dve.wait_ge(s.f_r, 1)
23	    own.add(k, e, m.y2T[:], ps, m.x_own[:], alone=True)
~~~

Send buffers follow the parity of a place, and the count awaited for their reuse follows x // 2; attn_out folds x0 and waits for a2a_x0. The grep was cut at forty lines, so it does not show every user. The question, from dex.fold_out in the schedule hunk, is which place, tensors and counts fold_out 1 uses in src/difft/exchange.py.

~~~text
$ cat -n src/difft/exchange.py | sed -n '1,60p'
1	from src.common import exchange, own, rows
2	from src.difft.config import A, C, D, G_A, G_M, GROUPS
3	from src.gptneo import out as neo_out
4	from src.order import E, Q
5	def tokens(g):
6	    return slice((GROUPS[g][0] + 1) * A, (GROUPS[g][-1] + 2) * A)
7	def hT(k, g):
8	    return (k.m.d_h0, k.m.d_h1, k.m.d_h2)[g][:]
9	def recv(k, g):
10	    return [k.m.d_recv[:, i + 1, :] for i in GROUPS[g]]
11	def send(k, g, x, n, rx):
12	    rows.complete(k.pool, k, n)
13	    src, read = exchange.buffer(k, x)
14	    t0, nt = GROUPS[g][0] + 1, len(GROUPS[g])
15	    exchange.scatter_rows(k, src[:, :nt, :D], k.m.d_recv[:, t0 : t0 + nt, :], rx, read, A)
16	def normed(k, g, name, x, gain, rx, load):
17	    e, q, w = E[name], Q[name], x.shape[2]
18	    own.rstd(k, e, q, w, 128, D, False, load)
19	    h, sent = own.buffer(k, q)
20	    own.apply(k, e, q, h[:, : C * w].rearrange("p (c t) -> p c t", c=C), x, 128, C, k.m.vc2[:, gain : gain + C])
21	    k.pool.wait_ge(k.s.ex_v, own.DVE * (e + 1))
22	    exchange.gather(k, h[:, : C * w], hT(k, g).rearrange("p r c t -> p r (c t)"), rx, sent)
23	def enter_fold(k, at, n, g):
24	    neo_out.fold(k, g)
25	    own.sums(k, E[f"d{g}"], Q[f"d{g}"], k.m.y0T[:, :C, tokens(g)], 128, C, mean=False)
26	def enter_norm(k, at, n, g, load):
27	    normed(k, g, f"d{g}", k.m.y0T[:, :C, tokens(g)], G_A, getattr(k.s, f"ag_i{g}"), load)
28	def attn_fold(k, at, n, g):
29	    m, s = k.m, k.s
30	    e, tok = E[f"p{g}"], tokens(g)
31	    x = m.res[:, :C, tok]
32	    ps = own.fold(k, e, (getattr(s, f"a2a_p{g}"), exchange.SENDERS), recv(k, g), m.sel16, 128, C, A)
33	    own.add(k, e, x, ps, m.y0T[:, :C, tok])
34	    own.sums(k, e, Q[f"p{g}"], x, 128, C, mean=False)
35	def attn_norm(k, at, n, g, load):
36	    normed(k, g, f"p{g}", k.m.res[:, :C, tokens(g)], G_M, getattr(k.s, f"ag_f{g}"), load)
37	def fold_out(k, at, n, g):
38	    m, s = k.m, k.s
39	    e = E[f"e{g}"]
40	    t0, t1 = GROUPS[g][0] * A, (GROUPS[g][-1] + 1) * A
41	    ps = own.fold(k, e, (getattr(s, f"a2a_e{g}"), exchange.SENDERS), recv(k, g), m.sel16, 128, C, A, alone=True)
42	    own.add(k, e, m.y1T[:, :, t0:t1], ps, m.res[:, :C, tokens(g)], alone=True)
~~~

fold_out takes its place from E, waits for a2a_e1 and adds ten to ex_v in one step, so the places in ROWS decide the count. The new order sends and folds e1 before x0. Does the kernel pass once ROWS lists e1 before x0, as the new schedule runs them?

PE waits for ex_v at 107 while it stands at 100. own.fold (own.py line 15) waits for 10 * e - 3, and order.py lists x0 at 10 and e1 at 11, so fold_out 1 waits for 107, a count that x0 brings about. The change puts dex.fold_out 1 before xex.attn_out in the last list of difft; before, attn_out stood in an earlier list. PE blocks at the e1 fold, ahead of the x0 fold of xex.attn_out, whose ex_v increments on DVE are the ones awaited. The change also runs down(1, 5) before xblocks.oproj, so e1 now comes before x0 in both computing and folding, while ROWS kept the old places.

~~~diff
--- a/src/order.py
+++ b/src/order.py
@@ -1,4 +1,4 @@
-ROWS = ("o0", "o1", "o2", "d0", "d1", "p0", "d2", "e0", "p1", "p2", "x0", "e1", "e2", "x1")
+ROWS = ("o0", "o1", "o2", "d0", "d1", "p0", "d2", "e0", "p1", "p2", "e1", "x0", "e2", "x1")
 E = {name: i for i, name in enumerate(ROWS)}
 Q = {name: i for i, name in enumerate(r for r in ROWS if r[0] != "e" and r != "x1")}
 
~~~

With e1 at 10 and x0 at 11, fold_out 1 waits for 97 and attn_out for 107, which e1 supplies. The buffers keep alternating, now e1 in part0 and x0 in part1, in the order of use. The deadlock should go and the kernel likely passes.

~~~text
tile_stack_gptneo_difft_gpt2xl.py: 40 modules, 1719 lines
Relative error of output 0 in the simulator: 4.188e-03
Relative error of output 1 in the simulator: 6.013e-03
Relative error of output 2 in the simulator: 7.322e-03
1 passed
~~~

The fix was run again with one part left out at a time (lines of the changed kernel):
- src/gptneo/exchange.py:16: needed; without it: E   concourse.bass_interp.WorkerRaceCondition: Worker process crashed during simulation: 1 (exit code 1), 3 (exit code 1), 7 (exit code 1)
- src/order.py:1: needed; without it: E   concourse.bass_interp.DeadlockException: Deadlock detected!

## Why

The change moves exchange.attn_fold 0 into t == 3, with values 3 alone between it and own_in.load 1, where DVE reads bank 7 (own_in.py line 19). own.fold's PE write to bank 7 waited for a2a_o0; the wait for s.res at 2 in exchange.py held DVE. The check reported PsumBankConflict on that pair; without the PE wait the final fix met a WorkerRaceCondition again.

The first try slipped in mending bank 7 alone: fold_out 1 now ran before attn_out while ROWS listed x0 before e1, so PE waited for ex_v at 107 with 100 reached. With the two swapped in ROWS, the check passed.

The kernel held where PE's waits before fold 0 covered DVE's read of bank 7 and the folds ran in the order of ROWS, and failed where either was missing.

Read before the verdict: src/schedule.py:1-80, src/gptneo/exchange.py:1-60, src/common/own.py:1-80, src/gptneo/own_in.py:1-30, src/gptneo/qkv.py:1-70, src/gptneo/oproj.py:1-50, src/gptneo/attn.py:1-76, lib/concourse/race_detector.pyi:108-186, src/gptneo/ffn.py:1-60.
